# Will this change to a Trainium2 kernel pass its check?

The kernel runs 3 model parts in a row (bertb, ebf, cerebras) on the 8 cores of one Trainium2 chip. It is written with Tile and Bass and kept as a source tree under src/, which a build step joins into one file. The check builds it, runs it in the instruction-level simulator with the race detector on, and compares the outputs with a reference. The source before the change passes.

## The change

~~~diff
--- a/src/bertb/attend.py
+++ b/src/bertb/attend.py
@@ -1,6 +1,7 @@
 from src.bertb import project
-from src.bertb.config import SEG0, T
+from src.bertb.config import LOC, SEG0, T
 from src.bertb.project import windows
+from src.common import exchange
 from src.common.types import ACT, ALU, AX
 CHUNKS = (("a", 0, 256), ("a", 256, 512), ("a", 768, 512), ("b", 256, 480), ("b", 0, 256))
 N_KEY = T // 128
@@ -30,9 +31,9 @@
     nc, att = k.nc, k.s.att
     m, g = units(c)[u][1], unit0(c) + u
     nc.vector.wait_ge(att["mx"], 2 * g + 2)
-    if g >= 4:
-        nc.vector.wait_ge(att["rw"], g - 3)
-    nc.vector.tensor_reduce(k.t["nm"][0:m, g % 4 : g % 4 + 1], k.t["pm"][0:m, 2 * g % 8 : 2 * g % 8 + 2], AX.X, ALU.max, negate=True).then_inc(att["nm"], 1)
+    if g >= 8:
+        nc.vector.wait_ge(att["rw"], g - 7)
+    nc.vector.tensor_reduce(k.t["nm"][0:m, g % 8 : g % 8 + 1], k.t["pm"][0:m, 2 * g % 8 : 2 * g % 8 + 2], AX.X, ALU.max, negate=True).then_inc(att["nm"], 1)
 def turn(k, c, u):
     nc, att = k.nc, k.s.att
     m, g = units(c)[u][1], unit0(c) + u
@@ -40,7 +41,7 @@
     if u == 0 and c >= 2:
         nc.tensor.wait_ge(att["mv"], c - 1)
     row = k.arena.bank(mix_bank(c), 1, m, 128 * u, row0=64)
-    nc.tensor.matmul(row, k.t["nm"][0:m, g % 4 : g % 4 + 1], k.t["ident"][0:m, 0:m], start=True, stop=True).then_inc(att["rw"], 1)
+    nc.tensor.matmul(row, k.t["nm"][0:m, g % 8 : g % 8 + 1], k.t["ident"][0:m, 0:m], start=True, stop=True).then_inc(att["rw"], 1)
 def row_copy(k, c):
     head, q0, nq = CHUNKS[c]
     k.nc.scalar.wait_ge(k.s.att["rw"], unit0(c + 1))
@@ -101,11 +102,16 @@
             by = lambda ap: ap.rearrange("p (g r q) -> p g r q", g=3, r=8)
         op = nc.vector.tensor_tensor(out, by(num), by(t["kept"][:, half, 0:nq]), ALU.mult)
     op.then_inc(att["mv"], 1)
+HALVES = [(c, u, half) for c in range(len(CHUNKS)) for u in range(len(units(c))) for half in range(2)]
+EARLY = 8
+def step(j):
+    return (j - EARLY) * 27 // 20 if j < 28 else 2 * j - 28
 def ahead(c, i):
-    u = len(units(c))
-    if i < 8:
-        return [(score, c, j // 2, j % 2) for j in range(2 * u) if 8 * j // (2 * u) == i]
-    return [(turn, c, j) for j in range(u) if (j == u - 1) == (i == 9)]
+    out = [(score, *HALVES[j]) for j in range(EARLY, len(HALVES)) if step(j) == N_KEY * c + i]
+    if i >= 8 and c + 1 < len(CHUNKS):
+        u = len(units(c + 1))
+        out += [(turn, c + 1, j) for j in range(u) if (j == u - 1) == (i == 9)]
+    return out
 def run(k, item):
     item[0](k, *item[1:])
     if item[0] is score and item[3] == 1:
@@ -119,14 +125,15 @@
     nc.scalar.wait_ge(s.pe, n.pe)
     nc.vector.wait_ge(s.pe, n.pe)
     nc.vector.memset(k.t["mixa"][:, T:], 0.0)
-    for u in range(2):
-        run(k, (score, 0, u, 0))
-        run(k, (score, 0, u, 1))
-        project.values(k, n, u)
+    for c in range(3):
+        for half in HALVES[2 * c : 2 * c + 2]:
+            run(k, (score, *half))
+        project.values(k, n, c)
     turn(k, 0, 0)
     turn(k, 0, 1)
     row_copy(k, 0)
-    project.values(k, n, 2)
+    for half in HALVES[6:EARLY]:
+        run(k, (score, *half))
     nc.tensor.wait_ge(s.act, n.act + 3)
     n = n._replace(pe=n.pe + 3, act=n.act + 3)
     for c in range(len(CHUNKS)):
@@ -137,7 +144,7 @@
             if i == 1 and c:
                 inverse(k, n, c - 1)
                 mix(k, n, c - 1)
-            for item in ahead(c + 1, i) if c + 1 < len(CHUNKS) else ():
+            for item in ahead(c, i):
                 run(k, item)
             product(k, c, i)
             if i + 2 < N_KEY:
@@ -147,7 +154,7 @@
     inverse(k, n, c)
     mix(k, n, c)
     return n._replace(act=n.act + 2 * len(CHUNKS), dve=n.dve + 4)
-def windows_of_a(k, n):
+def send_a(k, n):
     nc, s, t = k.nc, k.s, k.t
     nc.gpsimd.wait_ge(s.att["mv"], 3)
     nc.gpsimd.wait_ge(s.pool, n.pool)
@@ -155,5 +162,13 @@
     nc.gpsimd.tensor_copy(send[:, :, 0:64], t["mixa"][:, 0:SEG0].rearrange("p (r q) -> p r q", r=8)).then_inc(s.pool, 1)
     segs = windows(t["mixa"], SEG0 - 4, 40).rearrange("p (g r) q -> p g r q", g=3)
     nc.gpsimd.tensor_copy(send[:, :, 64:].rearrange("p r (g q) -> p g r q", g=3), segs).then_inc(s.pool, 1)
+    nc.gpsimd.wait_ge(s.pool, n.pool + 2)
+    scatter(k, slice(0, 64), "mix0a")
     return n._replace(pool=n.pool + 2)
+def send_b(k):
+    k.nc.gpsimd.wait_ge(k.s.att["mv"], len(CHUNKS))
+    scatter(k, slice(64, 128), "mix0b")
+def scatter(k, rows, sem):
+    t = k.t
+    exchange.scatter(k, t["recv"][rows, :, 0:LOC], t["send"][rows].rearrange("p r q -> p (r q)"), sem, "R p (S f) -> S p R f")
 
--- a/src/bertb/config.py
+++ b/src/bertb/config.py
@@ -10,6 +10,7 @@
 SEG0 = 512
 LOC = 64 + SEGS * WIN
 TILES = ((0, 64), (64, 120))
+WIDE = 64 + 128
 HALF = LOC // 2
 EPS = 1e-5
 
--- a/src/bertb/ffn.py
+++ b/src/bertb/ffn.py
@@ -1,11 +1,16 @@
-from src.bertb.config import D, EPS, LOC, TILES
+from src.bertb.config import D, EPS, LOC, TILES, WIDE
 from src.bertb.plan import B_DOWN, B_O
 from src.common import norm, stream, transpose
 from src.common.types import ACT, ALU
 from src.common.vec import column
 ORDER = (1, 0)
+COLS = {0: slice(0, 64), 1: slice(64, WIDE)}
 def pair(k, bank, m):
     return k.arena.bank(bank, m, 1024).rearrange("p (b x) -> p b x", b=2)[:, :, 0:384]
+def pads(k, n):
+    for name in ("recv", "x1T", "hidT"):
+        k.nc.gpsimd.memset(k.t[name][:, :, LOC:], 0.0).then_inc(k.s.pool, 1)
+    return n._replace(pool=n.pool + 3)
 def halves(ap):
     return ap.rearrange("p (b x) -> p b x", b=2)
 def project(k, n):
@@ -15,20 +20,22 @@
     nc.tensor.wait_ge(s.first["rows0"], 32)
     nc.tensor.wait_ge(s.att["mx"], 2 * 16)
     for i in ORDER:
-        m = TILES[i][1]
+        m = (64, 128)[i]
         for b in range(2):
             ps = pair(k, 2 * i, m)[:, b]
-            nc.tensor.matmul(ps, t["ident"][0:m, 0:m], t["own"][0:m, i, 384 * b : 384 * b + 384], start=True, stop=False)
+            nc.tensor.matmul(ps, t["ident"][0 : TILES[i][1], 0:m], t["own"][0 : TILES[i][1], i, 384 * b : 384 * b + 384], start=True, stop=False)
             nc.tensor.matmul(ps, t["ones"][0:1, 0:m], t["rows0"][0:1, B_O + 384 * b : B_O + 384 * b + 384], start=False, stop=False)
     for w in wo:
         stream.arrived(nc.tensor, s, w)
-    nc.tensor.wait_ge(s.rx["mix0"], 16)
+    nc.tensor.wait_ge(s.rx["mix0a"], 16)
+    nc.tensor.wait_ge(s.rx["mix0b"], 16)
+    nc.tensor.wait_ge(s.pool, n.pool)
     for i in ORDER:
-        first, m = TILES[i]
+        m = (64, 128)[i]
         for r in range(8):
             for b in range(2):
                 op = nc.tensor.matmul(
-                    pair(k, 2 * i, m)[:, b], t["recv"][:, r, first : first + m], wo[r % 2].tensor[:, r // 2, 384 * b : 384 * b + 384], start=False, stop=r == 7
+                    pair(k, 2 * i, m)[:, b], t["recv"][:, r, COLS[i]], wo[r % 2].tensor[:, r // 2, 384 * b : 384 * b + 384], start=False, stop=r == 7
                 )
         op.then_inc(s.pe, 1)
     return n._replace(pe=n.pe + 2)
@@ -66,21 +73,21 @@
             nc.tensor.wait_ge(s.act, n.act + h - 3)
         ps = k.arena.bank(h % 4, 128, LOC)
         for c in range(6):
-            op = nc.tensor.matmul(ps, w.tensor[:, c, 128 * (h % 6) : 128 * (h % 6) + 128], t["x1T"][:, c, :], start=c == 0, stop=c == 5)
+            op = nc.tensor.matmul(ps, w.tensor[:, c, 128 * (h % 6) : 128 * (h % 6) + 128], t["x1T"][:, c, 0:LOC], start=c == 0, stop=c == 5)
         op.then_inc(s.pe, 1)
         nc.scalar.wait_ge(s.pe, n.pe + h + 1)
         bias = t["vec"][:, column("bertb_b_up") + h : column("bertb_b_up") + h + 1]
-        nc.scalar.activation(out=t["hidT"][:, h, :], in_=ps, func=ACT.Gelu_apprx_tanh, bias=bias).then_inc(s.act, 1)
+        nc.scalar.activation(out=t["hidT"][:, h, 0:LOC], in_=ps, func=ACT.Gelu_apprx_tanh, bias=bias).then_inc(s.act, 1)
     return n._replace(pe=n.pe + 24, act=n.act + 24)
 def down(k, n):
     nc, s, t = k.nc, k.s, k.t
     for i in ORDER:
-        first, m = TILES[i]
+        m = (64, 128)[i]
         for b in range(2):
             ps = pair(k, 4 + 2 * i, m)[:, b]
             nc.tensor.matmul(ps, t["ones"][0:1, 0:m], t["rows0"][0:1, B_DOWN + 384 * b : B_DOWN + 384 * b + 384], start=True, stop=False)
             for c in range(3):
-                x1 = t["x1T"][:, 3 * b + c, first : first + m]
+                x1 = t["x1T"][:, 3 * b + c, COLS[i]]
                 nc.tensor.matmul(ps[:, 128 * c : 128 * c + 128], x1, t["ident"][:], start=False, stop=False)
     for h in range(24):
         w = k.u[f"bertb_down{h // 6}"]
@@ -88,10 +95,10 @@
             stream.arrived(nc.tensor, s, w)
         nc.tensor.wait_ge(s.act, n.act + h + 1)
         for i in ORDER:
-            first, m = TILES[i]
+            m = (64, 128)[i]
             for b in range(2):
                 op = nc.tensor.matmul(
-                    pair(k, 4 + 2 * i, m)[:, b], t["hidT"][:, h, first : first + m], w.tensor[:, h % 6, 384 * b : 384 * b + 384], start=False, stop=h == 23
+                    pair(k, 4 + 2 * i, m)[:, b], t["hidT"][:, h, COLS[i]], w.tensor[:, h % 6, 384 * b : 384 * b + 384], start=False, stop=h == 23
                 )
             if h == 23 or (h % 6 == 5 and i == ORDER[1]):
                 op.then_inc(s.pe, 1)
--- a/src/bertb/plan.py
+++ b/src/bertb/plan.py
@@ -1,5 +1,5 @@
 from concourse import bass
-from src.bertb.config import D, HALF, LOC, T
+from src.bertb.config import D, HALF, LOC, T, WIDE
 from src.common import arena as A
 from src.common.stream import Unit, by_chunks
 from src.common.types import BF16, F32
@@ -15,7 +15,7 @@
         ("qbn", [64, PAD], BF16, 50016),
         ("qb", [128, 8 * HALF], BF16, 52608),
         ("vab", [128, 10, 2, 128], BF16, 54080),
-        ("recv", [128, 8, LOC], BF16, 59200),
+        ("recv", [128, 8, WIDE], BF16, 59040),
         ("rows0", [1, 2112], BF16, 62144),
         ("own", [120, 2, D], BF16, 67136),
         ("gm_bm", [120, 2, D], BF16, 70208),
@@ -32,9 +32,9 @@
     ]
     ffn = [
         ("zhat", [120, 2, D], BF16, 15360),
-        ("x1T", [128, 6, LOC], BF16, 18432),
-        ("hidT", [128, 24, LOC], BF16, 20640),
-        ("tmp", [120, 2, D], F32, 29472),
+        ("x1T", [128, 6, WIDE], BF16, 18432),
+        ("hidT", [128, 24, WIDE], BF16, 20736),
+        ("tmp", [120, 2, D], F32, 29952),
     ]
     return A.table(arena, A.WORK, A.END, first + over_xs + ffn)
 PE_PROJECT, PE_VEC, PE_ATTEND, PE_OUT, PE_NORM, PE_UP, PE_DOWN, PE_END = 0, 16, 19, 22, 24, 28, 52, 57
--- a/src/common/sems.py
+++ b/src/common/sems.py
@@ -13,7 +13,7 @@
     sent: object
     done: object
 ATT = ("sc", "mx", "nm", "rw", "rc", "st", "ex", "av", "mv")
-RX = ("mix0", "key0", "key1", "val0", "val1", "hand", "seg2", "mix2a", "mix2b", "row2a", "row2b", "sum2a", "sum2b", "out0", "out1", "out2a", "out2b")
+RX = ("mix0a", "mix0b", "key0", "key1", "val0", "val1", "hand", "seg2", "mix2a", "mix2b", "row2a", "row2b", "sum2a", "sum2b", "out0", "out1", "out2a", "out2b")
 FIRST = ("pid", "wk", "wq", "wv", "x0", "x1", "x2", "x3", "x4", "vec", "row", "rows0", "xpad", "own", "bcast", "pbpad", "row1", "row2", "vec2", "xs2", "ebf_bias0", "ebf_bias1")
 def alloc(tc):
     new = tc.alloc_semaphore
--- a/src/schedule.py
+++ b/src/schedule.py
@@ -55,10 +55,9 @@
     n = vec.transpose(nc, s, n, k.arena, t["vec_rows"], t["ident"], t["vec"], 0)
     n = taps.gate(k, n)
     n = attend.emit(k, n)
-    n = attend.windows_of_a(k, n)
-    nc.gpsimd.wait_ge(s.att["mv"], len(attend.CHUNKS))
-    nc.gpsimd.wait_ge(s.pool, n.pool)
-    exchange.scatter(k, t["recv"][:], t["send"][:].rearrange("p r q -> p (r q)"), "mix0", "R p (S f) -> S p R f")
+    n = attend.send_a(k, n)
+    attend.send_b(k)
+    n = ffn.pads(k, n)
     n = taps.merge(k, n)
     n = ffn.project(k, n)
     nc.sync.wait_ge(s.pe, n.pe)
@@ -110,7 +109,7 @@
         cer_output.send(k, n, i)
     for i in range(2):
         exchange.collect(k, "out2" + "ab"[i], 1)
-    exchange.leave(k, 13, output.SENDS + ebf_output.SENDS + 2)
+    exchange.leave(k, 14, output.SENDS + ebf_output.SENDS + 2)
 def store(tc, outs, dram, t):
     nc = tc.nc
     with tc.If(nc.partition_id() == 0):
~~~

## Review

The diff rewrites the order of score and turn in attend.py, deepens the ring of nm from 4 to 8 columns and leaves the ring of pm at 8 columns. The first question is which waits in score, turn, row_copy and product guard the PSUM banks and rings that the new early scores reuse.

~~~text
$ cat -n src/bertb/attend.py | sed -n '1,80p'
1	from src.bertb import project
2	from src.bertb.config import SEG0, T
3	from src.bertb.project import windows
4	from src.common.types import ACT, ALU, AX
5	CHUNKS = (("a", 0, 256), ("a", 256, 512), ("a", 768, 512), ("b", 256, 480), ("b", 0, 256))
6	N_KEY = T // 128
7	N_UNIT = sum(-(-q // 128) for _, _, q in CHUNKS)
8	RING = 4
9	def units(c):
10	    _, q0, nq = CHUNKS[c]
11	    return [(q0 + u, min(128, nq - u)) for u in range(0, nq, 128)]
12	def unit0(c):
13	    return sum(len(units(i)) for i in range(c))
14	def mix_bank(c):
15	    return 7 - c % 2
16	def score(k, c, u, half):
17	    nc, att = k.nc, k.s.att
18	    head, (q, m) = CHUNKS[c][0], units(c)[u]
19	    j = 2 * (unit0(c) + u) + half
20	    banks = k.arena.bank(2 * (j % 2), m, 1024).rearrange("p (b x) -> p b x", b=2)
21	    if j >= 2:
22	        nc.tensor.wait_ge(att["mx"], j - 1)
23	    for b in range(2):
24	        key = 640 * half + 320 * b
25	        op = nc.tensor.matmul(banks[:, b, 0:320], k.t[f"q{head}"][:, q : q + m], k.t[f"k{head}"][:, key : key + 320], start=True, stop=True)
26	    op.then_inc(att["sc"], 1)
27	    nc.vector.wait_ge(att["sc"], j + 1)
28	    nc.vector.tensor_reduce(k.t["pm"][0:m, j % 8 : j % 8 + 1], banks[:, :, 0:320], AX.XY, ALU.max).then_inc(att["mx"], 1)
29	def negate(k, c, u):
30	    nc, att = k.nc, k.s.att
31	    m, g = units(c)[u][1], unit0(c) + u
32	    nc.vector.wait_ge(att["mx"], 2 * g + 2)
33	    if g >= 4:
34	        nc.vector.wait_ge(att["rw"], g - 3)
35	    nc.vector.tensor_reduce(k.t["nm"][0:m, g % 4 : g % 4 + 1], k.t["pm"][0:m, 2 * g % 8 : 2 * g % 8 + 2], AX.X, ALU.max, negate=True).then_inc(att["nm"], 1)
36	def turn(k, c, u):
37	    nc, att = k.nc, k.s.att
38	    m, g = units(c)[u][1], unit0(c) + u
39	    nc.tensor.wait_ge(att["nm"], g + 1)
40	    if u == 0 and c >= 2:
41	        nc.tensor.wait_ge(att["mv"], c - 1)
42	    row = k.arena.bank(mix_bank(c), 1, m, 128 * u, row0=64)
43	    nc.tensor.matmul(row, k.t["nm"][0:m, g % 4 : g % 4 + 1], k.t["ident"][0:m, 0:m], start=True, stop=True).then_inc(att["rw"], 1)
44	def row_copy(k, c):
45	    head, q0, nq = CHUNKS[c]
46	    k.nc.scalar.wait_ge(k.s.att["rw"], unit0(c + 1))
47	    k.nc.scalar.copy(k.t[f"q{head}"][64:65, q0 : q0 + nq], k.arena.bank(mix_bank(c), 1, nq, row0=64)).then_inc(k.s.att["rc"], 1)
48	def turned(k, c, i):
49	    nc, att = k.nc, k.s.att
50	    head, q0, nq = CHUNKS[c]
51	    e = N_KEY * c + i
52	    if i == 0:
53	        nc.tensor.wait_ge(att["rc"], c + 1)
54	    if e >= 2:
55	        nc.tensor.wait_ge(att["ex"], e - 1)
56	    nc.tensor.matmul(
57	        k.arena.bank(4 + e % 2, 128, nq), k.t[f"k{head}"][:, 128 * i : 128 * i + 128], k.t[f"q{head}"][:, q0 : q0 + nq], start=True, stop=True
58	    ).then_inc(att["st"], 1)
59	def exponential(k, c, i):
60	    nc, att = k.nc, k.s.att
61	    nq, e = CHUNKS[c][2], N_KEY * c + i
62	    nc.scalar.wait_ge(att["st"], e + 1)
63	    if e >= RING:
64	        nc.scalar.wait_ge(att["av"], e - RING + 1)
65	    nc.scalar.activation(out=k.t["pt"][:, e % RING, 0:nq], in_=k.arena.bank(4 + e % 2, 128, nq), func=ACT.Exp).then_inc(att["ex"], 1)
66	def product(k, c, i):
67	    nc, att = k.nc, k.s.att
68	    head, _, nq = CHUNKS[c]
69	    e = N_KEY * c + i
70	    nc.tensor.wait_ge(att["ex"], e + 1)
71	    nc.tensor.matmul(
72	        k.arena.bank(mix_bank(c), 128, nq), k.t["vab"][:, i, "ab".index(head), :], k.t["pt"][:, e % RING, 0:nq], start=i == 0, stop=i == N_KEY - 1
73	    ).then_inc(att["av"], 1)
74	def inverse(k, n, c):
75	    nc, s, att, t = k.nc, k.s, k.s.att, k.t
76	    nq = CHUNKS[c][2]
77	    nc.scalar.wait_ge(att["av"], N_KEY * (c + 1))
78	    if c:
79	        nc.scalar.wait_ge(att["mv"], c)
80	    nc.scalar.activation(out=t["rinv"][:, 0:nq], in_=k.arena.bank(mix_bank(c), 64, nq, row0=64), func=ACT.Ln).then_inc(s.act, 1)
~~~

Lines 66 to 73 show product reading vab of all ten key blocks on the tensor engine. The diff moves recv to 59040 while vab, at 54080 with 10*2*128 BF16 values, reaches 54080+5120=59200. The question is whether other tiles in the table lie across 59040 to 62144 and how many columns nm has there.

~~~text
$ cat -n src/bertb/plan.py | sed -n '1,60p'
1	from concourse import bass
2	from src.bertb.config import D, HALF, LOC, T
3	from src.common import arena as A
4	from src.common.stream import Unit, by_chunks
5	from src.common.types import BF16, F32
6	PAD = T + 8
7	def tensors(arena):
8	    first = [
9	        ("xs", [128, 10, D], BF16, 0),
10	        ("xT", [128, 6, PAD], BF16, 15360),
11	        ("wkqv", [128, 3, 6, 192], BF16, 30816),
12	        ("ka", [128, T], BF16, 42336),
13	        ("kb", [128, T], BF16, 44896),
14	        ("qa", [128, T], BF16, 47456),
15	        ("qbn", [64, PAD], BF16, 50016),
16	        ("qb", [128, 8 * HALF], BF16, 52608),
17	        ("vab", [128, 10, 2, 128], BF16, 54080),
18	        ("recv", [128, 8, LOC], BF16, 59200),
19	        ("rows0", [1, 2112], BF16, 62144),
20	        ("own", [120, 2, D], BF16, 67136),
21	        ("gm_bm", [120, 2, D], BF16, 70208),
22	        ("pm", [128, 8], F32, 73280),
23	        ("nm", [128, 16], BF16, 73312),
24	        ("y0", [120, 2, D], BF16, 73568),
25	    ]
26	    over_xs = [
27	        ("pt", [128, 4, 512], BF16, 0),
28	        ("mixa", [64, PAD], BF16, 4096),
29	        ("send", [128, 8, LOC], BF16, 6688),
30	        ("rinv", [64, 512], F32, 9632),
31	        ("kept", [64, 2, 480], F32, 11680),
32	    ]
33	    ffn = [
34	        ("zhat", [120, 2, D], BF16, 15360),
35	        ("x1T", [128, 6, LOC], BF16, 18432),
36	        ("hidT", [128, 24, LOC], BF16, 20640),
37	        ("tmp", [120, 2, D], F32, 29472),
38	    ]
39	    return A.table(arena, A.WORK, A.END, first + over_xs + ffn)
40	PE_PROJECT, PE_VEC, PE_ATTEND, PE_OUT, PE_NORM, PE_UP, PE_DOWN, PE_END = 0, 16, 19, 22, 24, 28, 52, 57
41	ATT = {"sc": 32, "mx": 32, "nm": 16, "rw": 16, "rc": 5, "st": 50, "ex": 50, "av": 50, "mv": 5}
42	B_KQV, B_O, B_DOWN = 0, 576, 1344
43	def units(ins):
44	    wo, up, down = ins["bertb_w_o"], ins["bertb_w_up"], ins["bertb_w_down"]
45	    lo, hi = slice(0, 64), slice(64, 128)
46	    out = []
47	    for h in range(2):
48	        a = bass.AP(wo, 128 * h * D, [[D, 64], [192 * D, 4], [1, D]])
49	        b = bass.AP(wo, 64 * D, [[D, 64], [192 * D, 4], [1, D]])
50	        out.append(Unit(f"bertb_wo{h}", [128, 4, D], [(lo, a), (hi, b)], PE_NORM))
51	    for b in range(4):
52	        src = up[:, 768 * b : 768 * b + 768].rearrange("(k p) n -> p k n", p=128)
53	        out.append(Unit(f"bertb_up{b}", [128, 6, 768], by_chunks(src, 3), PE_UP + 6 * b + 6))
54	    for b in range(4):
55	        src = down[768 * b : 768 * b + 768, :].rearrange("(k p) n -> p k n", p=128)
56	        out.append(Unit(f"bertb_down{b}", [128, 6, D], by_chunks(src, 3), PE_DOWN + b + 1 + b // 3))
57	    return out
~~~

The plan places recv, x1T and hidT by A.table over A.WORK to A.END, named in the diff through the import of src.common arena. The question is what table does with two tiles whose bytes overlap: does it refuse them, make one wait for the other, or merely place them?

~~~text
$ cat -n src/common/arena.py | sed -n '1,60p'
1	from src.common.types import BF16, F32, U8
2	BASE = 16512
3	SLOT = 9216
4	N_SLOT = 11
5	CONST = BASE + N_SLOT * SLOT
6	CONST_BYTES = 4096
7	DIAG = CONST + CONST_BYTES
8	DIAG_BYTES = 30720
9	WORK = DIAG + DIAG_BYTES
10	END = 229344
11	BANK = 512
12	class Arena:
13	    def __init__(self, nc, stack):
14	        self.nc = nc
15	        stack.enter_context(nc.sbuf_tensor("slab", [128, END - BASE], U8))
16	        self.psum = nc.alloc_psum_tensor("psum", [128, 8 * BANK], F32)
17	        self.psum16 = self.psum[:].bitcast(BF16)
18	    def place(self, name, shape, dtype, offset):
19	        assert BASE <= offset and offset % 32 == 0, (name, offset)
20	        return self.nc.alloc_sbuf_tensor_at(name, shape, dtype, offset=offset)
21	    def bank(self, b, rows, cols, lo=0, row0=0):
22	        return self.psum[row0 : row0 + rows, b * BANK + lo : b * BANK + lo + cols]
23	    def bank16(self, b, rows, cols, lo=0):
24	        return self.psum16[0:rows, 2 * b * BANK + lo : 2 * b * BANK + lo + cols]
25	def table(arena, base, limit, rows):
26	    out = {}
27	    for name, shape, dtype, offset in rows:
28	        size = 4 if dtype == F32 else 2
29	        for n in shape[1:]:
30	            size *= n
31	        assert base + offset + size <= limit, (name, base + offset + size, limit)
32	        out[name] = arena.place(name, shape, dtype, base + offset)
33	    return out
~~~

A.table at lines 25 to 33 checks the limit and places each tile; it refuses no overlap. The new recv would share 59040 to 59200 with vab, that is r=0, columns 0 to 79, against vab[:, 9, 1, 48:128]. The question is how exchange.scatter, named in the diff, writes recv: on which engine, from which cores, with which waits, and with which count leave closes.

~~~text
$ cat -n src/common/exchange.py | sed -n '1,75p'
1	from concourse import replica_groups as groups
2	N_CORE = 8
3	ARRIVED = 16
4	def scatter(k, out, in_, sem, pattern):
5	    k.nc.gpsimd.remote_dma_broadcast_einops(out, in_, remote_sem=k.s.rx[sem], local_sem=k.s.tx, rearrange=pattern)
6	def gather(k, out, in_, sem, pattern, **sizes):
7	    k.nc.gpsimd.remote_dma_broadcast_einops(out, in_, remote_sem=k.s.rx[sem], local_sem=k.s.tx, repeat=pattern, sizes=sizes or None)
8	def arms(k):
9	    for arm in k.nc.gpsimd.switch_core_id(n=128):
10	        rank = arm.logical % N_CORE
11	        phys = groups.logical_to_physical_core_id(arm.logical - rank)
12	        to = type(arm.pa).from_phys(phys)
13	        mask = groups.get_dma_mask_from_physical(arm.pa.phys, phys)
14	        def send(out, in_, sem):
15	            k.nc.gpsimd.remote_dma(
16	                out_ap=out, in_ap=in_, remote_sem=k.s.rx[sem], local_sem=k.s.sent, pid=to.pnc, routing_id=to.rid, dma_engine_mask=mask
17	            )
18	        yield rank, send
19	def collect(k, sem, count):
20	    for arm in k.nc.gpsimd.switch_core_id(n=128):
21	        if arm.logical % N_CORE == 0:
22	            k.nc.gpsimd.wait_ge(k.s.rx[sem], count * sum(engines(r) for r in range(N_CORE)))
23	    k.nc.gpsimd.nop().then_inc(k.s.done, 1)
24	def leave(k, broadcasts, sends):
25	    for arm in k.nc.gpsimd.switch_core_id(n=128):
26	        k.nc.gpsimd.wait_ge(k.s.sent, engines(arm.logical % N_CORE) * sends)
27	    k.nc.gpsimd.wait_ge(k.s.tx, ARRIVED * broadcasts)
28	def engines(rank):
29	    return 16 if rank < 4 else 8
~~~

The diff shows mv 3 as the count that lets send_a start, after three chunks. The question is where mix(c) of chunk 2 stands against product(3, 9) and product(4, 9) in the loop of emit, and which wait, if any, keeps the sending of head a behind those reads of vab.

~~~text
$ cat -n src/bertb/attend.py | sed -n '74,153p'
74	def inverse(k, n, c):
75	    nc, s, att, t = k.nc, k.s, k.s.att, k.t
76	    nq = CHUNKS[c][2]
77	    nc.scalar.wait_ge(att["av"], N_KEY * (c + 1))
78	    if c:
79	        nc.scalar.wait_ge(att["mv"], c)
80	    nc.scalar.activation(out=t["rinv"][:, 0:nq], in_=k.arena.bank(mix_bank(c), 64, nq, row0=64), func=ACT.Ln).then_inc(s.act, 1)
81	    nc.scalar.wait_ge(s.act, n.act + 2 * c + 1)
82	    nc.scalar.activation(out=t["rinv"][:, 0:nq], in_=t["rinv"][:, 0:nq], func=ACT.Exp, scale=-1.0).then_inc(s.act, 1)
83	def mix(k, n, c):
84	    nc, s, att, t = k.nc, k.s, k.s.att, k.t
85	    head, q0, nq = CHUNKS[c]
86	    num, rinv = k.arena.bank(mix_bank(c), 64, nq), t["rinv"][:, 0:nq]
87	    nc.vector.wait_ge(s.act, n.act + 2 * c + 2)
88	    if head == "a":
89	        nc.vector.tensor_tensor(t["mixa"][:, q0 : q0 + nq], num, rinv, ALU.mult).then_inc(att["mv"], 1)
90	        return
91	    dve = n.dve + 2 * (c - 3)
92	    for half in range(2):
93	        nc.vector.tensor_scalar(t["kept"][:, half, 0:nq], rinv, t["par"][0:64, 1 - half : 2 - half], None, ALU.mult).then_inc(s.dve, 1)
94	    for half in range(2):
95	        nc.vector.wait_ge(s.dve, dve + 1 + half)
96	        out = t["send"][64:128]
97	        if q0 == 0:
98	            out, by = out[:, :, 32 * half : 32 * half + 32], lambda ap: ap.rearrange("p (r q) -> p r q", r=8)
99	        else:
100	            out = out[:, :, 64:].rearrange("p r (g q) -> p g r q", g=3)[:, :, :, 20 * half : 20 * half + 20]
101	            by = lambda ap: ap.rearrange("p (g r q) -> p g r q", g=3, r=8)
102	        op = nc.vector.tensor_tensor(out, by(num), by(t["kept"][:, half, 0:nq]), ALU.mult)
103	    op.then_inc(att["mv"], 1)
104	def ahead(c, i):
105	    u = len(units(c))
106	    if i < 8:
107	        return [(score, c, j // 2, j % 2) for j in range(2 * u) if 8 * j // (2 * u) == i]
108	    return [(turn, c, j) for j in range(u) if (j == u - 1) == (i == 9)]
109	def run(k, item):
110	    item[0](k, *item[1:])
111	    if item[0] is score and item[3] == 1:
112	        negate(k, *item[1:3])
113	def emit(k, n):
114	    nc, s = k.nc, k.s
115	    nc.tensor.wait_ge(s.act, n.act)
116	    nc.tensor.wait_ge(s.dve, n.dve)
117	    nc.tensor.wait_ge(s.pool, 12)
118	    nc.scalar.preload_act_table_set("natural_log_exp_and_others")
119	    nc.scalar.wait_ge(s.pe, n.pe)
120	    nc.vector.wait_ge(s.pe, n.pe)
121	    nc.vector.memset(k.t["mixa"][:, T:], 0.0)
122	    for u in range(2):
123	        run(k, (score, 0, u, 0))
124	        run(k, (score, 0, u, 1))
125	        project.values(k, n, u)
126	    turn(k, 0, 0)
127	    turn(k, 0, 1)
128	    row_copy(k, 0)
129	    project.values(k, n, 2)
130	    nc.tensor.wait_ge(s.act, n.act + 3)
131	    n = n._replace(pe=n.pe + 3, act=n.act + 3)
132	    for c in range(len(CHUNKS)):
133	        turned(k, c, 0)
134	        turned(k, c, 1)
135	        for i in range(N_KEY):
136	            exponential(k, c, i)
137	            if i == 1 and c:
138	                inverse(k, n, c - 1)
139	                mix(k, n, c - 1)
140	            for item in ahead(c + 1, i) if c + 1 < len(CHUNKS) else ():
141	                run(k, item)
142	            product(k, c, i)
143	            if i + 2 < N_KEY:
144	                turned(k, c, i + 2)
145	        if c + 1 < len(CHUNKS):
146	            row_copy(k, c + 1)
147	    inverse(k, n, c)
148	    mix(k, n, c)
149	    return n._replace(act=n.act + 2 * len(CHUNKS), dve=n.dve + 4)
150	def windows_of_a(k, n):
151	    nc, s, t = k.nc, k.s, k.t
152	    nc.gpsimd.wait_ge(s.att["mv"], 3)
153	    nc.gpsimd.wait_ge(s.pool, n.pool)
~~~

Lines 137 to 142 put mix of chunk 2, whose increment brings mv to 3, before product(3, 1), so send_a can scatter rows 0 to 63 before product(3, 9) and product(4, 9) read vab. scatter itself has no wait. The next question is where recv, vab, qb, mix0, nm and pm are used, and what fills them.

~~~text
$ grep -rnE '"(recv|vab|qb|qbn|mix0|nm|pm|kb|x1T|hidT)"|mix0|windows_of_a' src
src/ebf/attend.py:29:    nc.vector.tensor_reduce(t["max_sum"][:, h : h + 1], ps, AX.X, ALU.max, negate=True).then_inc(att["nm"], 1)
src/ebf/attend.py:32:    nc.scalar.wait_ge(att["nm"], ATT["nm"] + h + 1)
src/schedule.py:58:    n = attend.windows_of_a(k, n)
src/schedule.py:61:    exchange.scatter(k, t["recv"][:], t["send"][:].rearrange("p r q -> p (r q)"), "mix0", "R p (S f) -> S p R f")
src/common/sems.py:15:ATT = ("sc", "mx", "nm", "rw", "rc", "st", "ex", "av", "mv")
src/common/sems.py:16:RX = ("mix0", "key0", "key1", "val0", "val1", "hand", "seg2", "mix2a", "mix2b", "row2a", "row2b", "sum2a", "sum2b", "out0", "out1", "out2a", "out2b")
src/bertb/project.py:11:    for name in ("qa", "ka", "kb", "qb"):
src/bertb/project.py:15:        nc.gpsimd.memset(t["vab"][:, :, head, HEAD:], 1.0).then_inc(s.pool, 1)
src/bertb/project.py:17:    for name in ("ka", "kb"):
src/bertb/project.py:69:        a, b = (t["ka"], t["kb"]) if j == 0 else (t["qa"], t["qbn"])
src/bertb/project.py:94:    nc.scalar.copy(t["vab"][:, 4 * c : 4 * c + tiles, :, 0:HEAD], v).then_inc(s.act, 1)
src/bertb/project.py:97:    nc.vector.memset(k.t["qbn"][:, T:], 0.0).then_inc(s.dve, 1)
src/bertb/project.py:100:    out = k.t["qb"][0:64, :]
src/bertb/project.py:101:    tokens = k.t["qbn"][:, 0:SEG0].rearrange("p (r q) -> p r q", r=8)
src/bertb/project.py:104:        (out[:, 256:].rearrange("p (w q) -> p w q", w=24), lambda half: windows(k.t["qbn"], SEG0 - 4 + 20 * half, 20)),
src/bertb/plan.py:13:        ("kb", [128, T], BF16, 44896),
src/bertb/plan.py:15:        ("qbn", [64, PAD], BF16, 50016),
src/bertb/plan.py:16:        ("qb", [128, 8 * HALF], BF16, 52608),
src/bertb/plan.py:17:        ("vab", [128, 10, 2, 128], BF16, 54080),
src/bertb/plan.py:18:        ("recv", [128, 8, LOC], BF16, 59200),
src/bertb/plan.py:22:        ("pm", [128, 8], F32, 73280),
src/bertb/plan.py:23:        ("nm", [128, 16], BF16, 73312),
src/bertb/plan.py:35:        ("x1T", [128, 6, LOC], BF16, 18432),
src/bertb/plan.py:36:        ("hidT", [128, 24, LOC], BF16, 20640),
src/bertb/plan.py:41:ATT = {"sc": 32, "mx": 32, "nm": 16, "rw": 16, "rc": 5, "st": 50, "ex": 50, "av": 50, "mv": 5}
src/bertb/ffn.py:25:    nc.tensor.wait_ge(s.rx["mix0"], 16)
src/bertb/ffn.py:31:                    pair(k, 2 * i, m)[:, b], t["recv"][:, r, first : first + m], wo[r % 2].tensor[:, r // 2, 384 * b : 384 * b + 384], start=False, stop=r == 7
src/bertb/ffn.py:49:        outs = [t["x1T"][:, c, first : first + m] for c in range(6)]
src/bertb/ffn.py:69:            op = nc.tensor.matmul(ps, w.tensor[:, c, 128 * (h % 6) : 128 * (h % 6) + 128], t["x1T"][:, c, :], start=c == 0, stop=c == 5)
src/bertb/ffn.py:73:        nc.scalar.activation(out=t["hidT"][:, h, :], in_=ps, func=ACT.Gelu_apprx_tanh, bias=bias).then_inc(s.act, 1)
src/bertb/ffn.py:83:                x1 = t["x1T"][:, 3 * b + c, first : first + m]
src/bertb/ffn.py:94:                    pair(k, 4 + 2 * i, m)[:, b], t["hidT"][:, h, first : first + m], w.tensor[:, h % 6, 384 * b : 384 * b + 384], start=False, stop=h == 23
src/bertb/attend.py:28:    nc.vector.tensor_reduce(k.t["pm"][0:m, j % 8 : j % 8 + 1], banks[:, :, 0:320], AX.XY, ALU.max).then_inc(att["mx"], 1)
src/bertb/attend.py:35:    nc.vector.tensor_reduce(k.t["nm"][0:m, g % 4 : g % 4 + 1], k.t["pm"][0:m, 2 * g % 8 : 2 * g % 8 + 2], AX.X, ALU.max, negate=True).then_inc(att["nm"], 1)
src/bertb/attend.py:39:    nc.tensor.wait_ge(att["nm"], g + 1)
src/bertb/attend.py:43:    nc.tensor.matmul(row, k.t["nm"][0:m, g % 4 : g % 4 + 1], k.t["ident"][0:m, 0:m], start=True, stop=True).then_inc(att["rw"], 1)
src/bertb/attend.py:72:        k.arena.bank(mix_bank(c), 128, nq), k.t["vab"][:, i, "ab".index(head), :], k.t["pt"][:, e % RING, 0:nq], start=i == 0, stop=i == N_KEY - 1
src/bertb/attend.py:150:def windows_of_a(k, n):
~~~

The exchange lines show that a broadcast carries a remote and a local semaphore and no handshake with the receivers. The question for project.py, which attend.py imports, is which engine writes vab and what has filled qb.

~~~text
$ cat -n src/bertb/project.py | sed -n '1,80p'
1	from concourse import bass
2	from src.bertb.config import HEAD, SEG0, T
3	from src.bertb.plan import B_KQV
4	from src.common.mm import accumulate
5	from src.common.types import ACT, ALU
6	CHUNKS = ((0, 512), (512, 512), (1024, 256))
7	SELECT = 8
8	def frames(k, n):
9	    nc, s, t = k.nc, k.s, k.t
10	    nc.gpsimd.wait_ge(s.pool, n.pool)
11	    for name in ("qa", "ka", "kb", "qb"):
12	        nc.gpsimd.memset(t[name][64:128, :], 0.0).then_inc(s.pool, 1)
13	    nc.gpsimd.wait_ge(s.pool, n.pool + 4)
14	    for head in range(2):
15	        nc.gpsimd.memset(t["vab"][:, :, head, HEAD:], 1.0).then_inc(s.pool, 1)
16	    nc.gpsimd.wait_ge(s.pool, n.pool + 6)
17	    for name in ("ka", "kb"):
18	        nc.gpsimd.memset(t[name][64:65, :], 1.0).then_inc(s.pool, 1)
19	    return n._replace(pool=n.pool + 8)
20	def select(k, n):
21	    nc, s, par = k.nc, k.s, k.t["par"]
22	    rows = k.t["rows0"][0:1, B_KQV : B_KQV + 576].rearrange("p (i c) -> p i c", i=3)
23	    nc.vector.wait_ge(s.first["row"], 48)
24	    nc.vector.wait_ge(s.dve, n.dve)
25	    for i, (w, p) in enumerate([(rows, 1)] + [(k.t["wkqv"][:, i], 128) for i in range(3)]):
26	        if i:
27	            nc.vector.wait_ge(s.first["w" + "kqv"[i - 1]], 16)
28	        nc.vector.tensor_scalar(w[:, :, 0:64], w[:, :, 0:64], par[0:p, 1:2], None, ALU.mult).then_inc(s.dve, 1)
29	        nc.vector.wait_ge(s.dve, n.dve + 2 * i + 1)
30	        nc.vector.scalar_tensor_tensor(w[:, :, 0:64], w[:, :, 128:192], par[0:p, 0:1], w[:, :, 0:64], ALU.mult, ALU.add).then_inc(s.dve, 1)
31	def transposes(k, n, lo, hi):
32	    nc, s, t = k.nc, k.s, k.t
33	    for i in range(lo, hi):
34	        bank = i % 4
35	        nc.tensor.wait_ge(s.first[f"x{i // 2}"], 16)
36	        if i >= 4:
37	            nc.tensor.wait_ge(s.act if i % 2 else s.dve, (n.act if i % 2 else n.dve) + evacs(i - 4))
38	        for c in range(6):
39	            op = nc.tensor.transpose(k.arena.bank16(bank, 128, 128, 128 * c), t["xs"][:, i, 128 * c : 128 * c + 128], t["ident"][:])
40	        op.then_inc(s.pe, 1)
41	        src = k.arena.bank16(bank, 128, 768).rearrange("p (c q) -> p c q", c=6)
42	        dst = t["xT"][:, :, 128 * i : 128 * i + 128]
43	        pe = n.pe + i + 2 * (i // 4) + 1
44	        if i % 2:
45	            nc.scalar.wait_ge(s.pe, pe)
46	            nc.scalar.copy(dst, src).then_inc(s.act, 1)
47	        else:
48	            nc.vector.wait_ge(s.pe, pe)
49	            nc.vector.tensor_copy(dst, src).then_inc(s.dve, 1)
50	def evacs(i):
51	    return i // 2 + 1 + 2 * (i // 4) + (SELECT if i % 2 == 0 and i >= 4 else 0)
52	def chunk(k, n, c):
53	    nc, s, t = k.nc, k.s, k.t
54	    lo, size = CHUNKS[c]
55	    done = min(4 * c + 4, 10)
56	    for j in range(2):
57	        g = 2 * c + j
58	        if c == 0:
59	            nc.tensor.wait_ge(s.dve, n.dve + 2 + 4 + 2 * j)
60	        if j == 0:
61	            nc.tensor.wait_ge(s.act, n.act + done // 2 + g)
62	            nc.tensor.wait_ge(s.dve, n.dve + done // 2 + g + (SELECT if c else 0))
63	        ps = k.arena.bank(4 + g % 4, 128, size)
64	        accumulate(nc, ps, [(t["wkqv"][:, j, i, 0:128], t["xT"][:, i, lo : lo + size]) for i in range(6)], stop=False)
65	        bias = t["rows0"][0:1, B_KQV + 192 * j : B_KQV + 192 * j + 128]
66	        accumulate(nc, ps, [(bias, t["ones"][0:1, 0:size])], start=False).then_inc(s.pe, 1)
67	        nc.vector.wait_ge(s.pe, n.pe + done + g + 1)
68	        nc.scalar.wait_ge(s.pe, n.pe + done + g + 1)
69	        a, b = (t["ka"], t["kb"]) if j == 0 else (t["qa"], t["qbn"])
70	        scale = 0.125 if j else 1.0
71	        nc.vector.tensor_scalar(a[0:64, lo : lo + size], ps[0:64], scale, None, ALU.mult).then_inc(s.dve, 1)
72	        nc.scalar.activation(out=b[0:64, lo : lo + size], in_=ps[64:128], func=ACT.Copy, scale=scale).then_inc(s.act, 1)
73	def emit(k, n):
74	    k.nc.tensor.wait_ge(k.s.pool, 4)
75	    for c in range(3):
76	        transposes(k, n, 4 * c, min(4 * c + 4, 10))
77	        if c == 0:
78	            select(k, n._replace(dve=n.dve + 2))
79	        chunk(k, n, c)
80	    return n._replace(pe=n.pe + 16, act=n.act + 11, dve=n.dve + 11 + SELECT)
~~~

The grep shows vab filled at project.py line 15 with ones and at line 94 with values, and read at attend.py line 72; recv has its reads in ffn.py and its write in schedule.py. The question for lines 81 to 112 is which banks values uses, against the scores that now stand between them.

~~~text
$ cat -n src/bertb/project.py | sed -n '81,115p'
81	def values(k, n, c):
82	    nc, s, t = k.nc, k.s, k.t
83	    lo, size = CHUNKS[c]
84	    tiles = size // 128
85	    if c == 2:
86	        nc.tensor.wait_ge(s.act, n.act + 1)
87	    for i in range(tiles):
88	        ps = k.arena.bank(4 + c % 2, 128, 128, 128 * i)
89	        accumulate(nc, ps, [(t["xT"][:, j, lo + 128 * i : lo + 128 * i + 128], t["wkqv"][:, 2, j, 0:128]) for j in range(6)], stop=False)
90	        op = accumulate(nc, ps, [(t["ones"][0:1, 0:128], t["rows0"][0:1, B_KQV + 384 : B_KQV + 512])], start=False)
91	    op.then_inc(s.pe, 1)
92	    nc.scalar.wait_ge(s.pe, n.pe + c + 1)
93	    v = k.arena.bank(4 + c % 2, 128, size).rearrange("p (i h c) -> p i h c", i=tiles, h=2)
94	    nc.scalar.copy(t["vab"][:, 4 * c : 4 * c + tiles, :, 0:HEAD], v).then_inc(s.act, 1)
95	def half_of_b(k, n):
96	    nc, s, par = k.nc, k.s, k.t["par"]
97	    nc.vector.memset(k.t["qbn"][:, T:], 0.0).then_inc(s.dve, 1)
98	    nc.vector.wait_ge(s.act, n.act)
99	    nc.vector.wait_ge(s.dve, n.dve + 1)
100	    out = k.t["qb"][0:64, :]
101	    tokens = k.t["qbn"][:, 0:SEG0].rearrange("p (r q) -> p r q", r=8)
102	    parts = (
103	        (out[:, 0:256].rearrange("p (r q) -> p r q", r=8), lambda half: tokens[:, :, 32 * half : 32 * half + 32]),
104	        (out[:, 256:].rearrange("p (w q) -> p w q", w=24), lambda half: windows(k.t["qbn"], SEG0 - 4 + 20 * half, 20)),
105	    )
106	    for dst, src in parts:
107	        nc.vector.tensor_scalar(dst, src(0), par[0:64, 1:2], None, ALU.mult).then_inc(s.dve, 1)
108	    for i, (dst, src) in enumerate(parts):
109	        nc.vector.wait_ge(s.dve, n.dve + 2 + i)
110	        nc.vector.scalar_tensor_tensor(dst, src(1), par[0:64, 0:1], dst, ALU.mult, ALU.add).then_inc(s.dve, 1)
111	    return n._replace(dve=n.dve + 5)
112	def windows(tensor, first, width):
113	    rows, cols = tensor.shape
114	    return bass.AP(tensor, first, [[cols, rows], [32, 24], [1, width]])
~~~

The diff hunk of schedule.py sits after attend.emit and replaces one scatter of 128 rows by two. The question is what stands before attend and after it on the gpsimd queue, which counts of pool reach merge and project, and whether any barrier holds the cores together between the scatter and the reads of vab.

~~~text
$ cat -n src/schedule.py | sed -n '25,85p'
25	        t = consts.tensors(arena) | bertb_plan.tensors(arena) | ebf_plan.tensors(arena) | cer_plan.tensors(arena)
26	        shapes = {"y0": [1280, 768], "y1": [768, 768], "y1_all": [256, 768], "xpad": [264, 768], "pbpad": [12, ebf_plan.PB]}
27	        dram = {name: nc.dram_tensor(f"{name}_rows", shape, BF16) for name, shape in shapes.items()}
28	        pid = nc.sync.partition_id()
29	        units = stream.place(arena, bertb_plan.units(ins) + ebf_plan.units(ins, dram["pbpad"], pid) + cer_plan.units(ins, pid))
30	        k = Kernel(nc, sems.alloc(tc), t, units, arena, ins, dram)
31	        done = {(k.s.done, 1): [dram["y0"][:]], (k.s.done, 2): [dram["y1"][:]], (k.s.done, 3): [t["y2_all0"][:]]}
32	        rest = [x[:] for name, x in t.items() if name != "y2_all0"] + [u.tensor[:] for u in units.values()]
33	        done[k.s.done, 4] = rest + [arena.psum[:]] + [dram[x][:] for x in ("y1_all", "xpad", "pbpad")]
34	        with tc.tile_critical(name="stack", done=done):
35	            n = bertb(k, pid)
36	            n = ebf(k, n, pid)
37	            cerebras(k, n, pid)
38	        store(tc, outs, dram, t)
39	def bertb(k, pid):
40	    nc, s, t = k.nc, k.s, k.t
41	    n = Counts()
42	    consts.load_id(nc, s, t)
43	    load.first_act(k)
44	    load.first_sync(k)
45	    n = consts.emit(nc, s, n, t)
46	    load.rows_sync(k)
47	    load.own_sync(k, pid)
48	    vec.load(nc, s, k.ins, t["vec_rows"])
49	    cer_load.columns(k, pid)
50	    ebf_load.position_bias(k)
51	    stream.load(nc, s, [u for u in k.u.values() if u.after <= bertb_plan.PE_OUT])
52	    n = project.frames(k, n)
53	    n = project.emit(k, n)
54	    n = project.half_of_b(k, n)
55	    n = vec.transpose(nc, s, n, k.arena, t["vec_rows"], t["ident"], t["vec"], 0)
56	    n = taps.gate(k, n)
57	    n = attend.emit(k, n)
58	    n = attend.windows_of_a(k, n)
59	    nc.gpsimd.wait_ge(s.att["mv"], len(attend.CHUNKS))
60	    nc.gpsimd.wait_ge(s.pool, n.pool)
61	    exchange.scatter(k, t["recv"][:], t["send"][:].rearrange("p r q -> p (r q)"), "mix0", "R p (S f) -> S p R f")
62	    n = taps.merge(k, n)
63	    n = ffn.project(k, n)
64	    nc.sync.wait_ge(s.pe, n.pe)
65	    ebf_load.rows(k)
66	    stream.load(nc, s, [u for u in k.u.values() if bertb_plan.PE_OUT < u.after <= ebf_plan.PE_ATTEND])
67	    n = ffn.norm_a(k, n)
68	    before_up = n
69	    ffn.up(k, n)
70	    n = ffn.down(k, before_up)
71	    n = ffn.norm_m(k, n, 1, bertb_plan.PE_END - 1)
72	    return taps.select(k, n)
73	def ebf(k, n, pid):
74	    n = norm_in.emit(k, n)
75	    n = ebf_project.keys(k, n)
76	    n = ebf_project.values(k, n)
77	    ebf_project.send(k, n)
78	    n = ffn.norm_m(k, n, 0, bertb_plan.PE_END)
79	    output.send(k, n)
80	    n = gate.up(k, n)
81	    n = gate.scale(k, n)
82	    n = ebf_project.queries(k, n)
83	    n = ebf_attend.emit(k, n)
84	    k.nc.sync.wait_ge(k.s.dve, n.dve)
85	    cer_load.rows(k, pid)
~~~

The grep shows recv and x1T and hidT used in ffn.py at lines 31, 49, 69, 73, 83 and 94. The question is which waits stand before the writes and reads there, so that the new pads, the 128-row operands and the later increments of pool can be ordered with them.

~~~text
$ cat -n src/bertb/ffn.py | sed -n '1,62p'
1	from src.bertb.config import D, EPS, LOC, TILES
2	from src.bertb.plan import B_DOWN, B_O
3	from src.common import norm, stream, transpose
4	from src.common.types import ACT, ALU
5	from src.common.vec import column
6	ORDER = (1, 0)
7	def pair(k, bank, m):
8	    return k.arena.bank(bank, m, 1024).rearrange("p (b x) -> p b x", b=2)[:, :, 0:384]
9	def halves(ap):
10	    return ap.rearrange("p (b x) -> p b x", b=2)
11	def project(k, n):
12	    nc, s, t = k.nc, k.s, k.t
13	    wo = [k.u[f"bertb_wo{h}"] for h in range(2)]
14	    nc.tensor.wait_ge(s.first["own"], 64)
15	    nc.tensor.wait_ge(s.first["rows0"], 32)
16	    nc.tensor.wait_ge(s.att["mx"], 2 * 16)
17	    for i in ORDER:
18	        m = TILES[i][1]
19	        for b in range(2):
20	            ps = pair(k, 2 * i, m)[:, b]
21	            nc.tensor.matmul(ps, t["ident"][0:m, 0:m], t["own"][0:m, i, 384 * b : 384 * b + 384], start=True, stop=False)
22	            nc.tensor.matmul(ps, t["ones"][0:1, 0:m], t["rows0"][0:1, B_O + 384 * b : B_O + 384 * b + 384], start=False, stop=False)
23	    for w in wo:
24	        stream.arrived(nc.tensor, s, w)
25	    nc.tensor.wait_ge(s.rx["mix0"], 16)
26	    for i in ORDER:
27	        first, m = TILES[i]
28	        for r in range(8):
29	            for b in range(2):
30	                op = nc.tensor.matmul(
31	                    pair(k, 2 * i, m)[:, b], t["recv"][:, r, first : first + m], wo[r % 2].tensor[:, r // 2, 384 * b : 384 * b + 384], start=False, stop=r == 7
32	                )
33	        op.then_inc(s.pe, 1)
34	    return n._replace(pe=n.pe + 2)
35	def norm_a(k, n):
36	    nc, s, t = k.nc, k.s, k.t
37	    gain = [t["vec"][:, column("bertb_g_a") + c : column("bertb_g_a") + c + 1] for c in range(6)]
38	    bias = [t["vec"][:, column("bertb_b_a") + c : column("bertb_b_a") + c + 1] for c in range(6)]
39	    for o, i in enumerate(ORDER):
40	        m = TILES[i][1]
41	        nc.vector.wait_ge(s.pe, n.pe - 1 + o)
42	        norm.stats(nc, s, n.dve + 3 * o, n.pool + 3 * o, pair(k, 2 * i, m), t["stat"], m, 16 * i, EPS, t["par"])
43	    for o, i in enumerate(ORDER):
44	        m = TILES[i][1]
45	        nc.scalar.wait_ge(s.pool, n.pool + 3 * o + 3)
46	        norm.normalize(nc, s, halves(t["zhat"][0:m, i, :]), pair(k, 2 * i, m), t["stat"], m, 16 * i)
47	    for o, i in enumerate(ORDER):
48	        first, m = TILES[i]
49	        outs = [t["x1T"][:, c, first : first + m] for c in range(6)]
50	        nc.tensor.wait_ge(s.act, n.act + o + 1)
51	        transpose.to_psum(nc, s, k.arena, t["zhat"][:, i, :], t["ident"], m, (4 + 2 * o, 5 + 2 * o))
52	        nc.vector.wait_ge(s.pe, n.pe + 2 * o + 1)
53	        transpose.out_dve(nc, s, k.arena, outs, gain, bias, m, 4 + 2 * o)
54	        nc.scalar.wait_ge(s.pe, n.pe + 2 * o + 2)
55	        transpose.out_act(nc, s, k.arena, outs, gain, bias, m, 5 + 2 * o)
56	    return n._replace(dve=n.dve + 12, pool=n.pool + 6, act=n.act + 8, pe=n.pe + 4)
57	def up(k, n):
58	    nc, s, t = k.nc, k.s, k.t
59	    nc.tensor.wait_ge(s.dve, n.dve)
60	    nc.tensor.wait_ge(s.act, n.act)
61	    for h in range(24):
62	        w = k.u[f"bertb_up{h // 6}"]
~~~

With recv placed over the end of vab, the order of the remote write decides the case. The question is where the library has the broadcast, so that any handshake before the write to recv can be seen.

~~~text
$ grep -rnE 'def remote_dma_broadcast|alloc_sbuf_tensor_at' lib/concourse
(library or docs, not printed)
~~~

Values uses banks 4 and 5 (line 88), so it does not meet the scores in banks 0 to 3, and schedule.py shows no barrier between attend and the scatter. The grep pointed to lib/concourse/bass.py lines 811 and 855. The question is whether the broadcast there takes any receive-side wait before it writes recv.

~~~text
$ cat -n lib/concourse/bass.py | sed -n '805,858p'
(library or docs, not printed)
~~~

The broadcast in lib/concourse/bass.py takes an optional barrier wait, which exchange.scatter does not pass, so those lines show no receive-side wait before recv is written. The bytes of recv at 59040 to 59200 are still the end of vab, read by product(3, 9) and product(4, 9) after mv has reached 3. The question is whether the check reports this write against those reads.

## Verdict

1. The change widens recv to 192 columns and moves it from 59200 to 59040, splits the scatter in two and issues scores earlier.
2. In plan.py, vab ends at 54080+10*2*128*2=59200. The old recv began there. The new one covers the last 160 bytes: recv r=0, columns 0 to 79, is vab[:, 9, 1, 48:128], head b's last values and ones. A.table (arena.py 25-33) checks the limit and refuses no overlap.
3. Before, the scatter waited on the sender for mv 5, and the tiles were disjoint. Now send_a scatters rows 0 to 63 after mv 3. That count is reached by mix(2) at c=3, i=1 (attend.py 137-139), while product(3, 9) and product(4, 9) still read vab[:, 9, 1] (lines 71-73). exchange.scatter passes no barrier, and the mix0a wait is in ffn.project, after the products. Rows 64 to 127 follow a sender's mv 5, which does not order another core's products.
4. Scores: nm has 16 columns, enough for 8; g waits for turn g-8. step puts the last scores of chunks 1 to 4 at 4, 14, 25 and 34, before turns from 8, 18, 28 and 38. Values uses banks 4 and 5, scores 0 to 3.
5. x1T, hidT and tmp abut at 20736 and 29952; up waits for nothing new on the pads, but project waits for pool. taps.merge was not read: its pool count stays open, weighed small.
6. The remote write to recv against the vab reads weighs most: likely a data race.

Forecast: data race.

## The check

~~~text
tile_stack_bertb_ebf_cerebras.py: 41 modules, 1892 lines
E   concourse.bass_interp.WorkerRaceCondition: Worker process crashed during simulation: 1 (exit code 1), 2 (exit code 1), 3 (exit code 1), 4 (exit code 1), 5 (exit code 1), 6 (exit code 1), 7 (exit code 1), 8 (exit code 1)
E   Worker 1 raised bass_rust.RaceCondition: Multi-core race on timed_kernel/vab_112: prior op issued by core 0, current op issued by core 0 (detected on core 0)
E   READ(timed_kernel/vab_112) without proper synchronization with prior op WRITE(timed_kernel/recv_113) that updates rx_mix0a to 2, but this READ only waited on rx_mix0a >= 0.
E   Prior Instruction I-1288 :  PL RemoteDMABroadcastHostgenTriggerAnt out=[dt.bfloat16@timed_kernel/recv_113_set:[[1536, 64], [192, 8], [1, 184]]] in=[dt.bfloat16@timed_kernel/send_122_set:[[1472, 64], [1, 1472]]] contiguous_bytes=368 remote_sem=144 remote_sem_name=rx_mix0a local_sem_update=SyncUpdate(sync_type='semaphore', id=162, ant_name='tx', update_mode='sem-add-imm', update_value=16, update_reg=None) src_stride_d=368 src_stride_i=262144 src_stride_j=0 dst_stride_s=384 dst_stride_i=262144 dst_stride_j=0 dim_i=64 dim_j=1 dst_shared=False cce=0 cce_dtype=0 replica_group_size=8 port_peer_only=False  layer=timed_kernel
E   Current Instruction I-1185 :  PE Matmult wait:S[att_ex]>=40 out=[dt.float32@psum_set+3072:[[4096, 128], [1, 480]]] in=[dt.bfloat16@timed_kernel/pt_120_set+1536:[[2048, 128], [1, 480]], dt.bfloat16@timed_kernel/vab_112_set+2432:[[2560, 128], [1, 128]]] start_tensor_calc=False stop_tensor_calc=True tile_size=(128, 128) tile_position=(0, 0)  update:S[att_av]++1 layer=timed_kernel
E   Prior WRITE AP: PhysicalAccessPattern(ap=[[1536, 64], [1, 184]], offset=0, dtype=dt.bfloat16, dynamic_ap_info=None, memref='timed_kernel/recv_113', memsetref='timed_kernel/recv_113_set', shape_register=None, bass_ap=None)
E   Current READ AP: PhysicalAccessPattern(ap=[[2560, 128], [1, 128]], offset=2432, dtype=dt.bfloat16, dynamic_ap_info=None, memref='timed_kernel/vab_112', memsetref='timed_kernel/vab_112_set', shape_register=None, bass_ap=None)
E   Shadow view of prior WRITE:537
E   Shadow view of current READ:547
E   Prior Instruction Traceback:
E     File "test_sim_stack_bertb_ebf_cerebras.py", line 1161, in test_tile_stack_bertb_ebf_cerebras
E       _rtest()
E     File "test_sim_stack_bertb_ebf_cerebras.py", line 867, in test_tile_stack_bertb_ebf_cerebras
E       _ret = tile_stack_bertb_ebf_cerebras_kernel(tc, ins, outs)
E     File "src/main.py:15, in tile_stack_bertb_ebf_cerebras_kernel
E       schedule__run(tc, ins, outs)
E     File "src/schedule.py:35, in schedule__run
E       n = schedule__bertb(k, pid)
E     File "src/schedule.py:58, in schedule__bertb
E       n = bertb_attend__send_a(k, n)
E     File "src/bertb/attend.py:166, in bertb_attend__send_a
E       bertb_attend__scatter(k, slice(0, 64), "mix0a")
E     File "src/bertb/attend.py:173, in bertb_attend__scatter
E       common_exchange__scatter(k, t["recv"][rows, :, 0:bertb_config__LOC], t["send"][rows].rearrange("p r q -> p (r q)"), sem, "R p (S f) -> S p R f")
E     File "src/common/exchange.py:5, in common_exchange__scatter
E       k.nc.gpsimd.remote_dma_broadcast_einops(out, in_, remote_sem=k.s.rx[sem], local_sem=k.s.tx, rearrange=pattern)
E     File "concourse/bass.py", line 830, in remote_dma_broadcast_einops
E   Current Instruction Traceback:
E     File "test_sim_stack_bertb_ebf_cerebras.py", line 1161, in test_tile_stack_bertb_ebf_cerebras
E       _rtest()
E     File "test_sim_stack_bertb_ebf_cerebras.py", line 867, in test_tile_stack_bertb_ebf_cerebras
E       _ret = tile_stack_bertb_ebf_cerebras_kernel(tc, ins, outs)
E     File "src/main.py:15, in tile_stack_bertb_ebf_cerebras_kernel
E       schedule__run(tc, ins, outs)
E     File "src/schedule.py:35, in schedule__run
E       n = schedule__bertb(k, pid)
E     File "src/schedule.py:57, in schedule__bertb
E       n = bertb_attend__emit(k, n)
E     File "src/bertb/attend.py:149, in bertb_attend__emit
...
E     File "src/bertb/attend.py:72, in bertb_attend__product
E       nc.tensor.matmul(
E   caused by RuntimeError: in instruction I-1185: OpDebugInfo(OpDebugInfoData { op_name: None, tensorizer_id: None, filename: Some("tile_stack_bertb_ebf_cerebras.py"), lineno: Some(439), bass_funcname: Some("bertb_attend__product"), kernel_name: Some("test_tile_stack_bertb_ebf_cerebras:timed_kernel"), 
E   (The other workers' errors are in this exception's `raised`, and on stderr.)
1 failed
~~~

## Finding the cause

The check reported a race between the scatter of send_a into recv and product reading vab[:, 9, 1]. recv at 59200 would end at 62272 and meet rows0, which now spans 62144 to 66368, while own begins at 67136. The question is which tiles of the other plans lie from 59200 to 67136, so that rows0 can be moved by 128 bytes.

~~~text
$ grep -rnE '\("[a-z0-9_{}]+", \[.*\], (BF16|F32|U8|I32), |A\.table|place\(|"[a-z0-9_]+", \[.*(5|6)[0-9]{4}\)' src
src/ebf/norm_in.py:21:    return n._replace(dve=n.dve + 9, pool=n.pool + 3, act=n.act + 7, pe=n.pe + 2)
src/ebf/hand.py:24:    return n._replace(dve=n.dve + 4, pool=n.pool + 3, act=n.act + 1, pe=n.pe + 1)
src/ebf/mlp.py:23:    return n._replace(dve=n.dve + 6, pool=n.pool + 3, act=n.act + 5, pe=n.pe + 2)
src/ebf/mlp.py:39:    return n._replace(pe=n.pe + 12, act=n.act + 12)
src/ebf/mlp.py:55:    n = n._replace(pe=n.pe + 12, act=n.act + 12)
src/ebf/mlp.py:60:    return n._replace(pe=n.pe + 1, dve=n.dve + 1, act=n.act + 1)
src/ebf/project.py:26:    return n._replace(pe=n.pe + 6, dve=n.dve + 3, act=n.act + 3)
src/ebf/project.py:43:    return n._replace(pe=n.pe + 2, dve=n.dve + 2, act=n.act + 1)
src/ebf/project.py:70:    return n._replace(pe=n.pe + 6, act=n.act + 6)
src/ebf/merge.py:40:    return n._replace(pe=n.pe + 8, dve=n.dve + 6, act=n.act + 4)
src/ebf/merge.py:71:    return n._replace(pe=n.pe + 4, dve=n.dve + 2, act=n.act + 1)
src/ebf/gate.py:32:    return n._replace(pe=n.pe + 27, act=n.act + 24, dve=n.dve + 5, pool=n.pool + 1)
src/ebf/gate.py:73:    return n._replace(dve=n.dve + 10, act=n.act + 5)
src/ebf/plan.py:23:    diagonals = A.table(arena, A.DIAG, A.WORK, [("dg7", [128, 12, 7, 128], BF16, 0), ("dg3", [128, 12, 3, 128], BF16, 21504)])
src/ebf/plan.py:24:    return diagonals | A.table(
src/ebf/plan.py:27:            ("rows1", [1, 2304], BF16, 0),
src/ebf/plan.py:28:            ("mixn", [128, D], BF16, 4608),
src/ebf/plan.py:33:            ("sq", [128, 12, LOC], BF16, 18272),
src/ebf/plan.py:34:            ("mean_g", [128, LOC], F32, 21152),
src/ebf/plan.py:35:            ("var_g", [LOC, 2], F32, 21632),
src/ebf/plan.py:36:            ("diag_g", [LOC, LOC], F32, 27840),
src/ebf/plan.py:37:            ("gated", [128, 12, MID], BF16, 22112),
src/ebf/plan.py:40:            ("ones_f", [128, 128], F32, 27328),
src/ebf/plan.py:41:            ("prob", [128, 2, D], BF16, 29344),
src/ebf/plan.py:43:            ("key_all", [128, 8, 6, OWN], BF16, 35648),
src/ebf/plan.py:44:            ("value_all", [128, 6, D], BF16, 44864),
src/ebf/plan.py:45:            ("xhat", [LOC, D], BF16, 54080),
src/ebf/plan.py:48:            ("key_own", [128, 6, OWN], BF16, 58496),
src/ebf/plan.py:49:            ("value_own", [OWN, D], BF16, 59648),
src/ebf/plan.py:51:            ("x2", [OWN, D], BF16, 65792),
src/ebf/plan.py:52:            ("xhat2", [OWN, D], BF16, 67328),
src/ebf/plan.py:55:            ("y1", [OWN, D], BF16, 61184),
src/ebf/plan.py:56:            ("hand_all", [128, 8, 6, 32], BF16, 62720),
src/ebf/plan.py:57:            ("max_sum", [LOC, 24], F32, 27232),
src/ebf/plan.py:58:            ("sel", [LOC, OWN], BF16, 27040),
src/ebf/plan.py:59:            ("ha_own", [128, 6, OWN], BF16, 68864),
src/ebf/plan.py:60:            ("xhat3", [32, D], BF16, 54080),
src/ebf/plan.py:61:            ("hand_own", [128, 6, 32], BF16, 58496),
src/ebf/taps.py:10:    return n._replace(pool=n.pool + 13)
src/ebf/taps.py:16:    return n._replace(pool=n.pool + 13)
(130 lines in all)
~~~

The diff leaves rows0 as a BF16 tile of 2112 columns in one partition, and project.py and ffn.py read it. Before it is moved, the question is which lines use rows0, recv or the plan offsets, and whether any address is written out by number elsewhere.

~~~text
$ grep -rnE 'rows0|"recv"|6(2144|6368|6496|2272)|59200|59040' src
src/common/sems.py:17:FIRST = ("pid", "wk", "wq", "wv", "x0", "x1", "x2", "x3", "x4", "vec", "row", "rows0", "xpad", "own", "bcast", "pbpad", "row1", "row2", "vec2", "xs2", "ebf_bias0", "ebf_bias1")
src/bertb/project.py:22:    rows = k.t["rows0"][0:1, B_KQV : B_KQV + 576].rearrange("p (i c) -> p i c", i=3)
src/bertb/project.py:65:        bias = t["rows0"][0:1, B_KQV + 192 * j : B_KQV + 192 * j + 128]
src/bertb/project.py:90:        op = accumulate(nc, ps, [(t["ones"][0:1, 0:128], t["rows0"][0:1, B_KQV + 384 : B_KQV + 512])], start=False)
src/bertb/plan.py:18:        ("recv", [128, 8, WIDE], BF16, 59040),
src/bertb/plan.py:19:        ("rows0", [1, 2112], BF16, 62144),
src/bertb/ffn.py:11:    for name in ("recv", "x1T", "hidT"):
src/bertb/ffn.py:20:    nc.tensor.wait_ge(s.first["rows0"], 32)
src/bertb/ffn.py:27:            nc.tensor.matmul(ps, t["ones"][0:1, 0:m], t["rows0"][0:1, B_O + 384 * b : B_O + 384 * b + 384], start=False, stop=False)
src/bertb/ffn.py:38:                    pair(k, 2 * i, m)[:, b], t["recv"][:, r, COLS[i]], wo[r % 2].tensor[:, r // 2, 384 * b : 384 * b + 384], start=False, stop=r == 7
src/bertb/ffn.py:88:            nc.tensor.matmul(ps, t["ones"][0:1, 0:m], t["rows0"][0:1, B_DOWN + 384 * b : B_DOWN + 384 * b + 384], start=True, stop=False)
src/bertb/attend.py:173:    exchange.scatter(k, t["recv"][rows, :, 0:LOC], t["send"][rows].rearrange("p r q -> p (r q)"), sem, "R p (S f) -> S p R f")
src/bertb/load.py:5:    nc, s, rows = k.nc, k.s, k.t["rows0"]
src/bertb/load.py:19:        nc.sync.dma_start(out=k.t["rows0"][0:1, col : col + D], in_=bass.AP(k.ins[name], 0, [[D, 1], [1, D]])).then_inc(s.first["rows0"], 16)
~~~

The grep of the tables shows key_all at 35648 and x2 at 65792. tmp now ends at 29952+6144=36096, over key_all, where it ended at 35616 before. The question is what the whole table of ebf holds, with the tiles that the grep left out.

~~~text
$ cat -n src/ebf/plan.py | sed -n '1,70p'
1	from concourse import bass
2	from src.bertb import plan as before
3	from src.common import arena as A
4	from src.common.stream import Unit, by_chunks
5	from src.common.types import BF16, F32
6	from src.ebf.config import D, LOC, MID, OWN
7	PE_NORM = before.PE_END
8	PE_KEYS = PE_NORM + 2
9	PE_VALUES = PE_KEYS + 6
10	PE_GATE = PE_VALUES + 2
11	PE_QUERIES = PE_GATE + 27
12	PE_ATTEND = PE_QUERIES + 6
13	PE_PROJECT = PE_ATTEND + 7
14	PE_MERGE = PE_PROJECT + 8
15	PE_NORM_M = PE_MERGE + 4
16	PE_UP = PE_NORM_M + 2
17	PE_DOWN = PE_UP + 12
18	PE_HAND = PE_DOWN + 1
19	PE_END = PE_HAND + 1
20	B_V, B_MERGE, B_DOWN = 0, 768, 1536
21	PB = 1552
22	def tensors(arena):
23	    diagonals = A.table(arena, A.DIAG, A.WORK, [("dg7", [128, 12, 7, 128], BF16, 0), ("dg3", [128, 12, 3, 128], BF16, 21504)])
24	    return diagonals | A.table(
25	        arena, A.WORK, A.END,
26	        [
27	            ("rows1", [1, 2304], BF16, 0),
28	            ("mixn", [128, D], BF16, 4608),
29	            ("mixT1", [128, 6, LOC], BF16, 6144),
30	            ("aT", [128, 12, LOC], BF16, 9632),
31	            ("uT", [128, 12, LOC], BF16, 12512),
32	            ("cT", [128, 12, LOC], BF16, 15392),
33	            ("sq", [128, 12, LOC], BF16, 18272),
34	            ("mean_g", [128, LOC], F32, 21152),
35	            ("var_g", [LOC, 2], F32, 21632),
36	            ("diag_g", [LOC, LOC], F32, 27840),
37	            ("gated", [128, 12, MID], BF16, 22112),
38	            ("pairT", [128, 12, MID], BF16, 24576),
39	            ("mT", [128, 12, OWN], BF16, 15392),
40	            ("ones_f", [128, 128], F32, 27328),
41	            ("prob", [128, 2, D], BF16, 29344),
42	            ("probT", [128, 2, 6, 128], BF16, 32416),
43	            ("key_all", [128, 8, 6, OWN], BF16, 35648),
44	            ("value_all", [128, 6, D], BF16, 44864),
45	            ("xhat", [LOC, D], BF16, 54080),
46	            ("haT", [128, 6, LOC], BF16, 55616),
47	            ("hgT", [128, 6, LOC], BF16, 57056),
48	            ("key_own", [128, 6, OWN], BF16, 58496),
49	            ("value_own", [OWN, D], BF16, 59648),
50	            ("qT", [128, 6, LOC], BF16, 61184),
51	            ("x2", [OWN, D], BF16, 65792),
52	            ("xhat2", [OWN, D], BF16, 67328),
53	            ("h2T", [128, 6, OWN], BF16, 68864),
54	            ("hid1T", [128, 12, OWN], BF16, 70016),
55	            ("y1", [OWN, D], BF16, 61184),
56	            ("hand_all", [128, 8, 6, 32], BF16, 62720),
57	            ("max_sum", [LOC, 24], F32, 27232),
58	            ("sel", [LOC, OWN], BF16, 27040),
59	            ("ha_own", [128, 6, OWN], BF16, 68864),
60	            ("xhat3", [32, D], BF16, 54080),
61	            ("hand_own", [128, 6, 32], BF16, 58496),
62	        ],
63	    )
64	def units(ins, pbpad, pid):
65	    w = lambda name, c0, c1: ins[f"ebf_w_{name}"][:, c0:c1].rearrange("(k p) n -> p k n", p=128)
66	    rows = lambda name, r0, r1: ins[f"ebf_w_{name}"][r0:r1, :].rearrange("(k p) n -> p k n", p=128)
67	    out = [
68	        Unit("ebf_k", [128, 6, D], by_chunks(w("k", 0, D), 3), PE_VALUES),
69	        Unit("ebf_v", [128, 6, D], by_chunks(w("v", 0, D), 3), PE_GATE),
70	    ]
~~~

Besides recv, the bytes 35648 to 36096 would be shared by tmp and key_all, and rows0 would shift over 66368 to 66496. The question is which lines use tmp, key_all, x2, xhat and rows1, to find who writes them.

~~~text
$ grep -rnE '"(tmp|key_all|value_all|x2|rows1|y0|xpad|pbpad|prob|mixn|own2|taps|key_own|value_own|xhat)"' src
src/ebf/norm_in.py:7:    x = t["y0"][0:LOC, 1, :]
src/ebf/norm_in.py:11:    norm.normalize(nc, s, t["xhat"][:], x, t["stat"], LOC, 16)
src/ebf/norm_in.py:13:    transpose.to_psum(nc, s, k.arena, t["xhat"], t["ident"], LOC, (0, 1))
src/ebf/mlp.py:14:    nc.scalar.copy(halves(t["x2"][:]), x).then_inc(s.act, 1)
src/ebf/mlp.py:45:        accumulate(nc, ps, [(t["ident"][0:OWN, 0:OWN], t["x2"][:, part])], stop=False)
src/ebf/mlp.py:46:        accumulate(nc, ps, [(t["ones"][0:1, 0:OWN], t["rows1"][0:1, B_DOWN + 384 * b : B_DOWN + 384 * b + 384])], start=False, stop=False)
src/ebf/project.py:19:        dst = t["key_own"][:, m, :].rearrange("p (g q) -> p g q", g=3)
src/ebf/project.py:37:        accumulate(nc, ps, [(t["ones"][0:1, 0:OWN], t["rows1"][0:1, B_V + 384 * b : B_V + 384 * b + 384])], stop=False)
src/ebf/project.py:40:    nc.vector.tensor_copy(t["value_own"][:, 0:384], pair(k.arena, 6, OWN)[:, 0]).then_inc(s.dve, 1)
src/ebf/project.py:42:    nc.scalar.copy(t["value_own"][:, 384:], pair(k.arena, 6, OWN)[:, 1]).then_inc(s.act, 1)
src/ebf/project.py:51:        to, mine = t["key_all"][:, :, part].rearrange("p r m q -> p r (m q)"), t["key_own"][:, part].rearrange("p m q -> p (m q)")
src/ebf/project.py:57:        exchange.gather(k, t["value_all"][:, :, part], t["value_own"][:, part], f"val{i}", "R (g i) f -> S (R i) g f", g=6)
src/ebf/merge.py:13:        op = nc.tensor.transpose(k.arena.bank16(c // 3, 128, LOC, LOC * (c % 3)), t["mixn"][0:LOC, 128 * c : 128 * c + 128], t["ident"][0:LOC, 0:LOC])
src/ebf/merge.py:48:        accumulate(nc, ps, [(t["sel"][:], t["y0"][0:LOC, 1, part])], stop=False)
src/ebf/merge.py:49:        accumulate(nc, ps, [(t["ones"][0:1, 0:OWN], t["rows1"][0:1, B_MERGE + 384 * b : B_MERGE + 384 * b + 384])], start=False, stop=False)
src/ebf/plan.py:27:            ("rows1", [1, 2304], BF16, 0),
src/ebf/plan.py:28:            ("mixn", [128, D], BF16, 4608),
src/ebf/plan.py:41:            ("prob", [128, 2, D], BF16, 29344),
src/ebf/plan.py:43:            ("key_all", [128, 8, 6, OWN], BF16, 35648),
src/ebf/plan.py:44:            ("value_all", [128, 6, D], BF16, 44864),
src/ebf/plan.py:45:            ("xhat", [LOC, D], BF16, 54080),
src/ebf/plan.py:48:            ("key_own", [128, 6, OWN], BF16, 58496),
src/ebf/plan.py:49:            ("value_own", [OWN, D], BF16, 59648),
src/ebf/plan.py:51:            ("x2", [OWN, D], BF16, 65792),
src/ebf/attend.py:25:        keys = rows_of(t["key_all"], h)[:, :, h // 2, 32 * g : 32 * g + 32].rearrange("p r (a i) -> p a r i", a=2)
src/ebf/attend.py:36:        out=t["prob"][0:LOC, h % 2, :], in_=k.arena.bank(2 * (h % 2), LOC, 768), func=ACT.Exp, bias=t["max_sum"][:, h : h + 1],
src/ebf/attend.py:46:        op = nc.tensor.transpose(k.arena.bank16(4 + h % 2, 128, 128, 128 * g), t["prob"][:, h % 2, 128 * g : 128 * g + 128], t["ident"][:])
src/ebf/attend.py:66:    accumulate(nc, ps, [(t["probT"][:, h % 2, g, :], t["value_all"][:, g, HEAD * h : HEAD * h + HEAD]) for g in range(6)]).then_inc(att["av"], 1)
src/ebf/attend.py:70:    nc.vector.memset(t["prob"][96:128], 0.0).then_inc(s.dve, 1)
src/ebf/attend.py:103:    nc.vector.tensor_tensor(t["mixn"][0:LOC, :].rearrange("p (h e) -> p h e", h=HEADS), mix, each, ALU.mult).then_inc(s.dve, 1)
src/ebf/load.py:4:    nc, s, pad, pb = k.nc, k.s, k.dram["pbpad"], k.ins["ebf_pos_bias"]
src/ebf/load.py:6:        nc.sync.dma_start(out=pad[:, lo:hi], in_=pb[:, src : src + hi - lo]).then_inc(s.first["pbpad"], 16)
src/ebf/load.py:7:    nc.sync.wait_ge(s.first["pbpad"], 48)
src/ebf/load.py:11:        nc.sync.dma_start(out=k.t["rows1"][0:1, col : col + 768], in_=bass.AP(k.ins[name], 0, [[768, 1], [1, 768]])).then_inc(s.first["row1"], 16)
src/schedule.py:26:        shapes = {"y0": [1280, 768], "y1": [768, 768], "y1_all": [256, 768], "xpad": [264, 768], "pbpad": [12, ebf_plan.PB]}
src/schedule.py:29:        units = stream.place(arena, bertb_plan.units(ins) + ebf_plan.units(ins, dram["pbpad"], pid) + cer_plan.units(ins, pid))
src/schedule.py:31:        done = {(k.s.done, 1): [dram["y0"][:]], (k.s.done, 2): [dram["y1"][:]], (k.s.done, 3): [t["y2_all0"][:]]}
src/schedule.py:33:        done[k.s.done, 4] = rest + [arena.psum[:]] + [dram[x][:] for x in ("y1_all", "xpad", "pbpad")]
src/common/sems.py:17:FIRST = ("pid", "wk", "wq", "wv", "x0", "x1", "x2", "x3", "x4", "vec", "row", "rows0", "xpad", "own", "bcast", "pbpad", "row1", "row2", "vec2", "xs2", "ebf_bias0", "ebf_bias1")
src/bertb/output.py:5:    y0, out = k.t["y0"], k.dram["y0"]
(48 lines in all)
~~~

The schedule calls norm_m of tile 1 before ebf_project.send and norm_m of tile 0 after it. The question for ffn.py from down on is which half of tmp each norm_m uses.

~~~text
$ cat -n src/bertb/ffn.py | sed -n '82,150p'
82	def down(k, n):
83	    nc, s, t = k.nc, k.s, k.t
84	    for i in ORDER:
85	        m = (64, 128)[i]
86	        for b in range(2):
87	            ps = pair(k, 4 + 2 * i, m)[:, b]
88	            nc.tensor.matmul(ps, t["ones"][0:1, 0:m], t["rows0"][0:1, B_DOWN + 384 * b : B_DOWN + 384 * b + 384], start=True, stop=False)
89	            for c in range(3):
90	                x1 = t["x1T"][:, 3 * b + c, COLS[i]]
91	                nc.tensor.matmul(ps[:, 128 * c : 128 * c + 128], x1, t["ident"][:], start=False, stop=False)
92	    for h in range(24):
93	        w = k.u[f"bertb_down{h // 6}"]
94	        if h % 6 == 0:
95	            stream.arrived(nc.tensor, s, w)
96	        nc.tensor.wait_ge(s.act, n.act + h + 1)
97	        for i in ORDER:
98	            m = (64, 128)[i]
99	            for b in range(2):
100	                op = nc.tensor.matmul(
101	                    pair(k, 4 + 2 * i, m)[:, b], t["hidT"][:, h, COLS[i]], w.tensor[:, h % 6, 384 * b : 384 * b + 384], start=False, stop=h == 23
102	                )
103	            if h == 23 or (h % 6 == 5 and i == ORDER[1]):
104	                op.then_inc(s.pe, 1)
105	    return n._replace(pe=n.pe + 29, act=n.act + 24)
106	def norm_m(k, n, i, pe):
107	    nc, s, t = k.nc, k.s, k.t
108	    m = TILES[i][1]
109	    col = lambda c: t["stat"][0:m, 16 * i + c : 16 * i + c + 1]
110	    ps, tmp = pair(k, 4 + 2 * i, m), t["tmp"][0:m, i, :]
111	    nc.vector.wait_ge(s.first["bcast"], 32)
112	    nc.vector.wait_ge(s.pe, pe)
113	    norm.stats(nc, s, n.dve, n.pool, ps, t["stat"], m, 16 * i, EPS, t["par"], shift=False)
114	    nc.vector.wait_ge(s.dve, n.dve + 3)
115	    nc.vector.scalar_tensor_tensor(halves(tmp), ps, col(norm.MEAN), halves(t["gm_bm"][0:m, 0, :]), ALU.subtract, ALU.mult).then_inc(s.dve, 1)
116	    nc.vector.wait_ge(s.dve, n.dve + 4)
117	    nc.vector.wait_ge(s.pool, n.pool + 2)
118	    nc.vector.scalar_tensor_tensor(t["y0"][0:m, i, :], tmp, col(norm.RSTD), t["gm_bm"][0:m, 1, :], ALU.mult, ALU.add).then_inc(s.dve, 1)
119	    return n._replace(dve=n.dve + 5, pool=n.pool + 2)
~~~

The plan's key_all is received from other cores, going by its shape of 8. The question for ebf/project.py is whether send writes key_all and value_all by remote DMA without a receive-side wait, and what it waits for on the sender.

~~~text
$ cat -n src/ebf/project.py | sed -n '1,70p'
1	from src.common import exchange, stream
2	from src.common.mm import accumulate, cols, pair
3	from src.common.types import ACT, ALU
4	from src.common.vec import column
5	from src.ebf.config import D, LOC, OWN, own
6	from src.ebf.plan import B_V
7	def keys(k, n):
8	    nc, s, t = k.nc, k.s, k.t
9	    w = k.u["ebf_k"]
10	    stream.arrived(nc.tensor, s, w)
11	    nc.tensor.wait_ge(s.dve, n.dve - 3)
12	    nc.tensor.wait_ge(s.act, n.act - 3)
13	    bias = cols(t["vec"], column("ebf_b_k"), 6)
14	    for m in range(6):
15	        if m >= 2:
16	            nc.tensor.wait_ge(s.act if m % 2 else s.dve, (n.act if m % 2 else n.dve) + m // 2)
17	        ps = k.arena.bank(2 + m % 2, 128, LOC)
18	        accumulate(nc, ps, [(w.tensor[:, c, 128 * m : 128 * m + 128], t["haT"][:, c, :]) for c in range(6)]).then_inc(s.pe, 1)
19	        dst = t["key_own"][:, m, :].rearrange("p (g q) -> p g q", g=3)
20	        if m % 2:
21	            nc.scalar.wait_ge(s.pe, n.pe + m + 1)
22	            nc.scalar.activation(out=dst, in_=own(ps), func=ACT.Identity, bias=bias[m]).then_inc(s.act, 1)
23	        else:
24	            nc.vector.wait_ge(s.pe, n.pe + m + 1)
25	            nc.vector.tensor_scalar(dst, own(ps), bias[m], None, ALU.add).then_inc(s.dve, 1)
26	    return n._replace(pe=n.pe + 6, dve=n.dve + 3, act=n.act + 3)
27	def values(k, n):
28	    nc, s, t = k.nc, k.s, k.t
29	    w = k.u["ebf_v"]
30	    stream.arrived(nc.tensor, s, w)
31	    nc.tensor.wait_ge(s.first["row1"], 48)
32	    nc.vector.tensor_copy(t["ha_own"][:].rearrange("p c (g q) -> p c g q", g=3), t["haT"][:].rearrange("p c (g q) -> p c g q", g=3)[:, :, :, 4:36]).then_inc(s.dve, 1)
33	    nc.tensor.wait_ge(s.dve, n.dve + 1)
34	    for b in range(2):
35	        ps = pair(k.arena, 6, OWN)[:, b]
36	        part = slice(384 * b, 384 * b + 384)
37	        accumulate(nc, ps, [(t["ones"][0:1, 0:OWN], t["rows1"][0:1, B_V + 384 * b : B_V + 384 * b + 384])], stop=False)
38	        accumulate(nc, ps, [(t["ha_own"][:, c, :], w.tensor[:, c, part]) for c in range(6)], start=False).then_inc(s.pe, 1)
39	    nc.vector.wait_ge(s.pe, n.pe + 1)
40	    nc.vector.tensor_copy(t["value_own"][:, 0:384], pair(k.arena, 6, OWN)[:, 0]).then_inc(s.dve, 1)
41	    nc.scalar.wait_ge(s.pe, n.pe + 2)
42	    nc.scalar.copy(t["value_own"][:, 384:], pair(k.arena, 6, OWN)[:, 1]).then_inc(s.act, 1)
43	    return n._replace(pe=n.pe + 2, dve=n.dve + 2, act=n.act + 1)
44	def send(k, n):
45	    nc, s, t = k.nc, k.s, k.t
46	    nc.gpsimd.wait_ge(s.tx, 16)
47	    for i in range(2):
48	        nc.gpsimd.wait_ge(s.dve, n.dve - 3 + i)
49	        nc.gpsimd.wait_ge(s.act, n.act - 3 + 2 * i)
50	        part = slice(3 * i, 3 * i + 3)
51	        to, mine = t["key_all"][:, :, part].rearrange("p r m q -> p r (m q)"), t["key_own"][:, part].rearrange("p m q -> p (m q)")
52	        exchange.gather(k, to, mine, f"key{i}", "R p f -> S p R f")
53	    nc.gpsimd.wait_ge(s.dve, n.dve)
54	    nc.gpsimd.wait_ge(s.act, n.act)
55	    for i in range(2):
56	        part = slice(384 * i, 384 * i + 384)
57	        exchange.gather(k, t["value_all"][:, :, part], t["value_own"][:, part], f"val{i}", "R (g i) f -> S (R i) g f", g=6)
58	def queries(k, n):
59	    nc, s, t = k.nc, k.s, k.t
60	    w = k.u["ebf_q"]
61	    stream.arrived(nc.tensor, s, w)
62	    bias = cols(t["vec"], column("ebf_b_q"), 6)
63	    for m in range(6):
64	        if m >= 2:
65	            nc.tensor.wait_ge(s.act, n.act + m - 1)
66	        ps = k.arena.bank(6 + m % 2, 128, LOC)
67	        accumulate(nc, ps, [(w.tensor[:, c, 128 * m : 128 * m + 128], t["haT"][:, c, :]) for c in range(6)]).then_inc(s.pe, 1)
68	        nc.scalar.wait_ge(s.pe, n.pe + m + 1)
69	        nc.scalar.activation(out=t["qT"][:, m, :], in_=ps, func=ACT.Identity, bias=bias[m], scale=0.125).then_inc(s.act, 1)
70	    return n._replace(pe=n.pe + 6, act=n.act + 6)
~~~

In ebf/project.py, send writes key_all by a gather without a receive-side wait, so tmp half 1, moved and now reaching 36096, would likely race with it; norm_m of tile 0 uses tmp half 0. Line 46 there waits for tx 16, though two scatters now precede it. The question is which lines wait on tx and how many broadcasts stand before each.

~~~text
$ grep -rnE 's\.tx|exchange\.(scatter|gather)|class .*Sem|tx' src
src/ebf/hand.py:7:    nc.gpsimd.wait_ge(s.tx, 80)
src/ebf/hand.py:10:    exchange.gather(k, k.dram["y1_all"][:, :], x, "seg2", "R p f -> S (R p) f")
src/ebf/hand.py:23:    exchange.gather(k, t["hand_all"][:].rearrange("p r c q -> p r (c q)"), t["hand_own"][:].rearrange("p c q -> p (c q)"), "hand", "R p f -> S p R f")
src/ebf/project.py:46:    nc.gpsimd.wait_ge(s.tx, 16)
src/ebf/project.py:52:        exchange.gather(k, to, mine, f"key{i}", "R p f -> S p R f")
src/ebf/project.py:57:        exchange.gather(k, t["value_all"][:, :, part], t["value_own"][:, part], f"val{i}", "R (g i) f -> S (R i) g f", g=6)
src/common/exchange.py:5:    k.nc.gpsimd.remote_dma_broadcast_einops(out, in_, remote_sem=k.s.rx[sem], local_sem=k.s.tx, rearrange=pattern)
src/common/exchange.py:7:    k.nc.gpsimd.remote_dma_broadcast_einops(out, in_, remote_sem=k.s.rx[sem], local_sem=k.s.tx, repeat=pattern, sizes=sizes or None)
src/common/exchange.py:27:    k.nc.gpsimd.wait_ge(k.s.tx, ARRIVED * broadcasts)
src/common/sems.py:3:class Sems(NamedTuple):
src/common/sems.py:12:    tx: object
src/common/sems.py:29:        tx=new("tx"),
src/cerebras/mlp.py:72:        exchange.scatter(k, t["sum_all"][:, :, i, :], t["part"][:, i, :], "sum2" + "ab"[i], "R p (S c) -> S p R c")
src/cerebras/attend.py:38:        exchange.gather(k, t["mix_all"][:, :, part], t["mix_own"][:, part], sem, "R p f -> S p R f")
src/cerebras/out.py:24:        exchange.gather(k, t["row_all"][:, :, i, :].bitcast(F32), t["row_own"][:, i, :].bitcast(F32), "row2" + "ab"[i], "R p f -> S p R f")
src/build.py:35:            if isinstance(n, ast.Name) and not isinstance(n.ctx, ast.Load):
src/build.py:87:            assert isinstance(n.ctx, ast.Load) and n.lineno == n.end_lineno, f"{at}: not supported"
src/bertb/attend.py:173:    exchange.scatter(k, t["recv"][rows, :, 0:LOC], t["send"][rows].rearrange("p r q -> p (r q)"), sem, "R p (S f) -> S p R f")
~~~

The table of ebf has x2 at 65792 as the tile over 66368 to 66496, and cer_plan places tiles too, as schedule.py line 25 shows. The question is which tiles of the cerebras plan have bytes from 62144 to 67136 or from 29472 to 36096.

~~~text
$ grep -rnE '\("|A\.table|\[128|, [0-9]+\)' src/cerebras/plan.py
17:    return A.table(
20:            ("hT", [128, 12, T], BF16, 0),
21:            ("rows2", [1, 640], BF16, 9632),
22:            ("kc", [128, 2, T], BF16, 10912),
23:            ("qa2", [128, T], BF16, 11936),
24:            ("qb_raw", [128, T], BF16, 12448),
25:            ("qb2", [128, 128], BF16, 12960),
26:            ("vc", [128, 2, T], BF16, 13216),
27:            ("mask", [128, 3, T], BF16, 28320),
28:            ("prob2", [128, 3, T], BF16, 14240),
29:            ("prob2T", [128, 3, 2, 128], BF16, 15776),
30:            ("mix_own", [128, 384], BF16, 17312),
31:            ("xs2", [128, 2, COLS], BF16, 18080),
32:            ("row_own", [128, 2, COLS + 12], BF16, 18848),
33:            ("soft", [128, 8], F32, 19680),
34:            ("mix_all", [128, 8, 384], BF16, 19712),
35:            ("row_all", [128, 8, 2, COLS + 12], BF16, 25856),
36:            ("xhat4", [128, 2, D], BF16, 32416),
37:            ("y2_all0", [128, D], BF16, 32416),
38:            ("y2_all1", [128, D], BF16, 35488),
39:            ("h4T", [128, 12, T], BF16, 38560),
40:            ("hid4T", [128, 6, T], BF16, 44704),
41:            ("part", [128, 2, D], BF16, 47776),
42:            ("sum_all", [128, 8, 2, COLS], BF16, 53920),
43:            ("y2", [128, 2, COLS], BF16, 60064),
49:    for i, name in enumerate("kqv"):
51:        a = w[:, bass.ds(pid % 2 * 256, 128)].rearrange("(k p) n -> p k n", p=128)
52:        b = w[:, 128:256].rearrange("(k p) n -> p k n", p=128)
53:        out.append(Unit(f"cerebras_{name}", [128, 12, 256], [((heads, heads, slice(0, 128)), a), ((heads, heads, slice(128, 256)), b)], PE_PROJECT + 2 * i + 2))
54:    rows = lambda name: ins[f"cerebras_w_{name}"][:, :].rearrange("(k p) n -> p k n", p=128)
55:    out.append(Unit("cerebras_o", [128, 12, COLS], by_chunks(rows("o"), 6), PE_NORM))
57:        out.append(Unit(f"cerebras_up{b}", [128, 6, HID], by_chunks(rows("up")[:, 6 * b : 6 * b + 6], 3), PE_DOWN))
59:        out.append(Unit(f"cerebras_down{b}", [128, 6, 768], by_chunks(rows("down")[:, :, 768 * b : 768 * b + 768], 3), PE_SUM))
~~~

The grep of tx shows waits at project.py line 46 (16) and hand.py line 7 (80) that still count one scatter for mix. The question left open before is what taps.merge and taps.select wait on in the pool count, now that pads adds 3 to it.

~~~text
$ grep -rnE 'def |pool|wait|return' src/ebf/taps.py
4:def gate(k, n):
5:    k.nc.gpsimd.wait_ge(k.s.dve, n.dve)
6:    k.nc.gpsimd.wait_ge(k.s.pool, n.pool)
8:    k.nc.gpsimd.tensor_scalar(b_q, b_q, 0.125, None, ALU.mult).then_inc(k.s.pool, 1)
10:    return n._replace(pool=n.pool + 13)
11:def merge(k, n):
13:    k.nc.gpsimd.tensor_scalar(mid, mid, 1.0, None, ALU.add).then_inc(k.s.pool, 1)
14:    k.nc.gpsimd.wait_ge(k.s.pool, n.pool + 1)
16:    return n._replace(pool=n.pool + 13)
17:def select(k, n):
18:    k.nc.gpsimd.memset(k.t["ones_f"][:], 1.0).then_inc(k.s.pool, 1)
19:    k.nc.gpsimd.tensor_copy(k.t["sel"][:].rearrange("p (g q) -> p g q", g=3), own(k.t["ident"][0:LOC, 0:LOC])).then_inc(k.s.pool, 1)
20:    return n._replace(pool=n.pool + 2)
21:def diagonals(k, out, first, taps):
26:        k.nc.gpsimd.tensor_tensor(t[out][:, c], eye, tap.unsqueeze(2).broadcast_to(shape), ALU.mult).then_inc(k.s.pool, 1)
~~~

The pads raise pool by 3 and send_a adds 2 as before, so a fixed count of pool elsewhere would now be reached by other increments. The question is which lines in src wait on pool with a written-out number.

~~~text
$ grep -rnE 'wait_ge\((k\.)?(nc\.)?(k\.)?s\.pool, [0-9A-Z]|rows2|"xs2"|consts_pool' src
src/common/sems.py:17:FIRST = ("pid", "wk", "wq", "wv", "x0", "x1", "x2", "x3", "x4", "vec", "row", "rows0", "xpad", "own", "bcast", "pbpad", "row1", "row2", "vec2", "xs2", "ebf_bias0", "ebf_bias1")
src/cerebras/mlp.py:79:    bias = (t["ones"][0:1, 0:128], t["rows2"][0:1, B_DOWN : B_DOWN + COLS])
src/cerebras/project.py:49:        accumulate(nc, ps, [(t["ones"][0:1, 0:128], t["rows2"][0:1, B_V : B_V + 256])], stop=False)
src/cerebras/plan.py:21:            ("rows2", [1, 640], BF16, 9632),
src/cerebras/plan.py:31:            ("xs2", [128, 2, COLS], BF16, 18080),
src/cerebras/load.py:13:    nc, t, ins = k.nc, k.t["rows2"], k.ins
src/cerebras/load.py:34:    k.nc.sync.dma_start(out=k.t["xs2"][:], in_=rows).then_inc(k.s.first["xs2"], 16)
src/cerebras/out.py:10:    nc.tensor.wait_ge(s.first["xs2"], 16)
src/cerebras/out.py:12:        accumulate(nc, bank(i), [(t["ident"][:], t["xs2"][:, i, :]), (t["ones"][0:1, 0:128], t["rows2"][0:1, B_O : B_O + COLS])], stop=False)
src/bertb/project.py:74:    k.nc.tensor.wait_ge(k.s.pool, 4)
src/bertb/attend.py:123:    nc.tensor.wait_ge(s.pool, 12)
~~~

In those lines taps.merge waits for a count passed in, n.pool + 1, and taps.select holds no wait; the two written-out pool waits printed stand in project.py and attend.py, before pads. The patch puts recv back at 59200, moves rows0 by 128 bytes into the gap before own, ends tmp at 35648, where key_all begins, and counts two scatters in tx. The question is what the check reports.

The message names the scatter of send_a (rx_mix0a) writing recv and product reading vab at element 2432, which is i=9, head b. plan.py line 18 put recv at 59040, 160 bytes inside vab, which ends at 59200. The scatter needs mv 3; product(3, 9) follows and waits for ex 40, not for mix0a. Two more effects of the change were read: tmp, moved to 29952, ends at 36096 inside key_all at 35648, which peers write without a wait on norm_m; and the split scatter leaves the tx waits of 16 and 80 one broadcast short. At 29504 tmp half 0 covers the end of hidT, but norm_m of tile 0 waits for PE_END, after down.

~~~diff
--- a/src/bertb/plan.py
+++ b/src/bertb/plan.py
@@ -15,8 +15,8 @@
         ("qbn", [64, PAD], BF16, 50016),
         ("qb", [128, 8 * HALF], BF16, 52608),
         ("vab", [128, 10, 2, 128], BF16, 54080),
-        ("recv", [128, 8, WIDE], BF16, 59040),
-        ("rows0", [1, 2112], BF16, 62144),
+        ("recv", [128, 8, WIDE], BF16, 59200),
+        ("rows0", [1, 2112], BF16, 62272),
         ("own", [120, 2, D], BF16, 67136),
         ("gm_bm", [120, 2, D], BF16, 70208),
         ("pm", [128, 8], F32, 73280),
@@ -34,7 +34,7 @@
         ("zhat", [120, 2, D], BF16, 15360),
         ("x1T", [128, 6, WIDE], BF16, 18432),
         ("hidT", [128, 24, WIDE], BF16, 20736),
-        ("tmp", [120, 2, D], F32, 29952),
+        ("tmp", [120, 2, D], F32, 29504),
     ]
     return A.table(arena, A.WORK, A.END, first + over_xs + ffn)
 PE_PROJECT, PE_VEC, PE_ATTEND, PE_OUT, PE_NORM, PE_UP, PE_DOWN, PE_END = 0, 16, 19, 22, 24, 28, 52, 57
--- a/src/ebf/hand.py
+++ b/src/ebf/hand.py
@@ -4,7 +4,7 @@
 def emit(k, n):
     nc, s, t = k.nc, k.s, k.t
     m, x = 32, t["y1"][0:32, :]
-    nc.gpsimd.wait_ge(s.tx, 80)
+    nc.gpsimd.wait_ge(s.tx, 96)
     nc.gpsimd.wait_ge(s.dve, n.dve)
     nc.gpsimd.wait_ge(s.act, n.act)
     exchange.gather(k, k.dram["y1_all"][:, :], x, "seg2", "R p f -> S (R p) f")
--- a/src/ebf/project.py
+++ b/src/ebf/project.py
@@ -43,7 +43,7 @@
     return n._replace(pe=n.pe + 2, dve=n.dve + 2, act=n.act + 1)
 def send(k, n):
     nc, s, t = k.nc, k.s, k.t
-    nc.gpsimd.wait_ge(s.tx, 16)
+    nc.gpsimd.wait_ge(s.tx, 32)
     for i in range(2):
         nc.gpsimd.wait_ge(s.dve, n.dve - 3 + i)
         nc.gpsimd.wait_ge(s.act, n.act - 3 + 2 * i)
~~~

The check likely passes: recv, rows0 and own no longer share bytes with vab or each other, tmp ends where key_all begins, and both tx waits cover the two scatters. The remaining risk is a tile whose overlap was not read.

~~~text
tile_stack_bertb_ebf_cerebras.py: 41 modules, 1892 lines
Relative error of output 0 in the simulator: 3.541e-03
Relative error of output 1 in the simulator: 5.658e-03
Relative error of output 2 in the simulator: 6.308e-03
1 passed
~~~

The fix was run again with one part left out at a time (lines of the changed kernel):
- src/bertb/plan.py:18: needed; without it: E   concourse.bass_interp.WorkerRaceCondition: Worker process crashed during simulation: 1 (exit code 1), 2 (exit code 1), 3 (exit code 1), 4 (exit code 1), 5 (exit code 1), 6 (exit code 1), 7 (exit c
- src/bertb/plan.py:37: needed; without it: E   concourse.bass_interp.WorkerRaceCondition: Worker process crashed during simulation: 2 (exit code 1), 3 (exit code 1), 4 (exit code 1), 5 (exit code 1), 6 (exit code 1), 7 (exit code 1), 8 (exit c
- src/ebf/hand.py:7: needed; without it: E   concourse.bass_interp.WorkerRaceCondition: Worker process crashed during simulation: 1 (exit code 1), 2 (exit code 1), 3 (exit code 1), 4 (exit code 1), 5 (exit code 1), 6 (exit code 1), 7 (exit c
- src/ebf/project.py:46: needed; without it: E   concourse.bass_interp.WorkerRaceCondition: Worker process crashed during simulation: 1 (exit code 1), 2 (exit code 1), 3 (exit code 1), 4 (exit code 1), 5 (exit code 1), 6 (exit code 1), 7 (exit c

## Why

In plan.py the change put recv at 59040, 160 bytes inside vab, which ends at 59200. The changed kernel failed with a RaceCondition: the scatter of send_a, which needs mv 3 and raises rx_mix0a, wrote recv, while product read vab[:, 9, 1] after a wait on att_ex, not on rx_mix0a. With the patch the check passed; without its part at plan.py:18 a WorkerRaceCondition came back. So it did without the tmp edit or either tx edit, but those lines are cut before any tile or semaphore is named: that tmp reached into key_all and the tx waits were one broadcast short comes from the source. In these runs recv over the end of vab failed, with no wait holding the scatter behind product's reads, while recv starting where vab ends held, before the change and in the version that passed.

Read before the verdict: src/bertb/attend.py:1-80, src/bertb/plan.py:1-60, src/common/arena.py:1-60, src/common/exchange.py:1-75, src/bertb/attend.py:74-153, src/bertb/project.py:1-80, src/bertb/project.py:81-115, src/schedule.py:25-85, src/bertb/ffn.py:1-62, lib/concourse/bass.py:805-858.
